# Will this change to a Trainium2 kernel pass its check?

The kernel runs 3 model parts in a row (ast, owsm, falcon3) on the 8 cores of one Trainium2 chip. It is written with Tile and Bass and kept as a source tree under src/, which a build step joins into one file. The check builds it, runs it in the instruction-level simulator with the race detector on, and compares the outputs with a reference. The source before the change passes.

## The change

~~~diff
--- a/src/ast/enter.py
+++ b/src/ast/enter.py
@@ -5,6 +5,8 @@
 BANK = 2
 def clear(k):
     k.pool.wait_ge(k.s.const, 3)
+    k.pool.memset(k.t.k[:], 0.0).then_inc(k.s.const, 1)
+    k.pool.wait_ge(k.s.const, 4)
     for layer in range(cfg.LAYERS):
         mem = k.pool.memset(getattr(k.t, f"a{layer}_o")[64:128, 1::2, :], 0.0)
     mem.then_inc(k.s.const, 1)
--- a/src/ast/layer.py
+++ b/src/ast/layer.py
@@ -6,30 +6,37 @@
 def wait_loads(k, engine, layer, first, count):
     for i in range(cfg.FIRST_LOAD + cfg.LOADS * layer + first, cfg.FIRST_LOAD + cfg.LOADS * layer + first + count):
         engine.wait_ge(k.s.ring[i % RING], 16 * (i // RING + 1))
-def fold_qkv(k, layer, pid):
+def _qkv(k, layer):
     t = k.t
+    at, g = cfg.bias_col(layer, 0), cfg.G_A + 6 * layer
+    return getattr(t, f"a{layer}_qkv"), t.vec0[:, g:g + 6], t.vec0[:, cfg.B_Q + layer:cfg.ROWS:2], t.bias[:, at:at + 3]
+def _up(k, layer):
+    t = k.t
+    at, g, own = cfg.bias_col(layer, 3), cfg.G_M + 6 * layer, cfg.B_UP + 3 * layer
+    return getattr(t, f"a{layer}_up"), t.vec0[:, g:g + 6], t.vec0[:, own:own + 3], t.bias[:, at:at + 3]
+def fold_products(k, layer, banks):
+    t = k.t
+    k.pe.wait_ge(k.s.pick, layer + 1)
+    b = cfg.B_A + 6 * layer
+    fold.products(k, _qkv(k, layer)[0], cfg.TILES, 3, t.vec0b[:, b:b + 6], banks[0])
+    wait_loads(k, k.pe, layer, cfg.UP, 1)
+    b = cfg.B_M + 6 * layer
+    fold.products(k, _up(k, layer)[0], cfg.TILES, 3, t.vec0b[:, b:b + 6], banks[1])
+def fold_finish(k, layer, banks):
+    for i, what in enumerate((_qkv, _up)):
+        w, gain, own, out = what(k, layer)
+        fold.finish(k, w, cfg.TILES, 3, gain, own, out, banks[i], 2 * layer + i)
+def pick(k, layer, pid):
     wait_loads(k, k.dve, layer, cfg.QKV, 3)
     enter.pick(k, layer, pid)
-    k.pe.wait_ge(k.s.pick, layer + 1)
-    at = cfg.bias_col(layer, 0)
-    a, b = cfg.G_A + 6 * layer, cfg.B_A + 6 * layer
-    fold.fold(k, getattr(t, f"a{layer}_qkv"), cfg.TILES, 3, t.vec0[:, a:a + 6], t.vec0b[:, b:b + 6],
-              t.vec0[:, cfg.B_Q + layer:cfg.ROWS:2], t.bias[:, at:at + 3], (3, 5)[layer], 2 * layer)
-def fold_up(k, layer):
-    t = k.t
-    wait_loads(k, k.pe, layer, cfg.UP, 1)
-    at = cfg.bias_col(layer, 3)
-    g, b, own = cfg.G_M + 6 * layer, cfg.B_M + 6 * layer, cfg.B_UP + 3 * layer
-    fold.fold(k, getattr(t, f"a{layer}_up"), cfg.TILES, 3, t.vec0[:, g:g + 6], t.vec0b[:, b:b + 6],
-              t.vec0[:, own:own + 3], t.bias[:, at:at + 3], (3, 5)[layer], 2 * layer + 1)
 def center(k, layer, c, half):
     at = 4 * layer + 2 * half + c + 1
-    norm.center(k, c, cfg.TILES, (4, 5)[c] if half == 0 else (6, 1)[c], 14 * layer + 7 * half, at, at, (0, 2)[half])
+    norm.center(k, c, cfg.TILES, (4, 5)[c] if half == 0 else (6, 1)[c], 14 * layer + 7 * half, at, at)
 def scale(k, layer, c, half):
     t = k.t
     e = cfg.EXCHANGES * layer + 4 * half + c
     norm.scale(k, c, cfg.TILES, (4, 5)[c] if half == 0 else (6, 1)[c], 14 * layer + 7 * half, t.eps[:, 0:1],
-               (t.an0, t.an1)[c], (t.ag0, t.ag1)[c], e, e - 4 if e >= 4 else None, (0, 2)[half])
+               (t.an0, t.an1)[c], (t.ag0, t.ag1)[c], e, e - 4 if e >= 4 else None)
 def carry(k, layer, half):
     at = (cfg.B_O, cfg.B_DOWN)[half] + 6 * layer
     for c in range(2):
@@ -43,33 +50,33 @@
     elif layer == 0:
         k.pe.wait_ge(s.fin, 3)
     project.project(k, c, getattr(t, f"a{layer}_qkv"), (t.ag0, t.ag1)[c], cfg.TILES, ((6, 7, 0), (1, 2, 3))[c], t.bias[:, at:at + 3],
-                    cfg.EXCHANGES * layer + c, 6 * layer, 4 * layer)
+                    cfg.EXCHANGES * layer + c, 6 * layer, 6 * layer)
 def attend(k, layer):
     t, s = k.t, k.s
     e = cfg.EXCHANGES * layer
     at = cfg.bias_col(layer, 2)
-    project.turn_v(k, 4, 4 * layer, layer)
+    project.turn_v(k, 4, 6 * layer, layer)
     mixes = (t.mixs0, t.mixs1)
     def send(c):
         mix = mixes[c][:].rearrange("p (s t) -> p s t", s=8)
         exchange.scatter(k, e + 2 + c, (t.mixg0, t.mixg1)[c][:], mix, "R p S t -> S p R t")
     for i in (2, 3, 6, 7):
         k.act.wait_ge(s.sent[i], 16 * layer)
-    attention.attention(k, t.bias[:, at:at + 1], 10 * layer, 2 * layer + 2, 4 * layer + 4, layer + 1,
+    attention.attention(k, t.bias[:, at:at + 1], 10 * layer, 2 * layer + 2, 6 * layer + 6, layer + 1,
                         lambda i: mixes[i // 3][:, i % 3 * 128:i % 3 * 128 + 128], {3: lambda: send(0), 5: lambda: send(1)},
-                        lambda step: None)
+                        lambda step: warm.warm(k, 7, 4 if step == 1 else 1))
 def mix_out(k, layer, c, tiles):
     t, s = k.t, k.s
     got, width = (t.mixg0, t.mixg1)[c], (48, 32)[c]
     mm = local.product(k, getattr(t, f"a{layer}_o"), got, 8, tiles, width, (7, 0)[c])
     if cfg.TILES - 1 in tiles:
         mm.then_inc(s.acc, 1)
-def between(k, layer):
+def between(k, layer, before, beside):
     s = k.s
     e = cfg.EXCHANGES * layer
     wait_loads(k, k.pe, layer, cfg.O_EVEN, 2)
-    warm.warm(k, 2, 8)
     k.pe.wait_ge(s.mix, 5 * layer + 5)
+    before()
     k.pe.wait_ge(s.arr[e + 2], 16)
     mix_out(k, layer, 0, range(0, 6))
     residual.add(k, 0, cfg.TILES, 7, 4 * layer + 1, 4 * layer + 1)
@@ -80,6 +87,7 @@
     mix_out(k, layer, 1, range(3, 6))
     residual.add(k, 1, cfg.TILES, 0, 4 * layer + 2, 4 * layer + 2)
     center(k, layer, 1, 1)
+    beside()
     scale(k, layer, 1, 1)
     carry(k, layer, 1)
     k.act.preload_act_table(AF.Gelu_apprx_tanh)
@@ -105,7 +113,7 @@
 def close_chunk(k, layer, c):
     mlp.sums(k, c, cfg.TILES, (2, 3)[c], cfg.EXCHANGES * layer + 6 + c)
     residual.add(k, c, cfg.TILES, (2, 3)[c], 4 * layer + 3 + c, 4 * layer + 3 + c)
-def layer(k, n, pid, late, ahead):
+def layer(k, n, late, before, beside, ahead):
     k.pe.wait_ge(k.s.da, 6 * n)
     k.pe.wait_ge(k.s.dd, 6 * n)
     for c in range(2):
@@ -115,13 +123,10 @@
         scale(k, n, c, 0)
     late()
     carry(k, n, 0)
-    if n == 0:
-        fold_qkv(k, 0, pid)
-        fold_up(k, 0)
     for c in range(2):
         project_chunk(k, n, c)
     attend(k, n)
-    between(k, n)
+    between(k, n, before, beside)
     ahead()
     for c in range(2):
         feed_chunk(k, n, c)
--- a/src/common/arena.py
+++ b/src/common/arena.py
@@ -31,7 +31,6 @@
     "ag0": (GATHER, [8, 6, 48], BF16),
     "ag1": (GATHER + 6144, [8, 6, 32], BF16),
     "q": (WORK, [640], BF16),
-    "k": (WORK + 1280, [640], BF16),
     "v": (WORK + 2560, [5, 128], BF16),
     "p": (WORK + 3840, [3, 640], BF16),
     "pt": (WORK + 7680, [3, 640], BF16),
@@ -44,6 +43,7 @@
     "hid": (WORK, [3, 640], BF16),
     "psrc0": (WORK + 3840, [8, 384], BF16),
     "psrc1": (WORK + 9984, [8, 256], BF16),
+    "k": (BRANCH + 20480, [2, 640], BF16),
     "vt": (INBOX, [640], BF16),
     "pdst0": (INBOX, [8, 384], BF16),
     "pdst1": (INBOX + 6144, [8, 256], BF16),
@@ -88,8 +88,8 @@
     "f_src": (BRANCH + 12512, [16, 96], BF16),
     "f_dst": (BRANCH + 15584, [2, 8, 96], BF16),
     "f_fin": (BRANCH + 18656, [2, 96], BF16),
-    "f_row": (BRANCH + 19040, [2, 128], BF16),
-    "f_all": (BRANCH + 19552, [8, 2, 128], BF16),
+    "f_row": (BRANCH + 23040, [2, 128], BF16),
+    "f_all": (BRANCH + 23552, [8, 2, 128], BF16),
     "f_gu0": (W_AST + 22528, [7, 2048], BF16),
     "f_gu1": (W_OWSM, [2, 2048], BF16),
     "f_gu2": (W_OWSM + 26624, [3, 2048], BF16),
--- a/src/common/attention.py
+++ b/src/common/attention.py
@@ -4,12 +4,11 @@
 HALF = 320
 def _scores(k, u, u0, posb):
     t, s = k.t, k.s
-    h = slice(u % 2 * 64, u % 2 * 64 + 64)
-    i = u // 2
+    h, i = u % 2, u // 2
     if u >= 2:
         k.pe.wait_ge(s.m if posb else s.p, u0 + u - 1)
     for half in range(2):
-        mm = k.pe.matmul(t.ps[:, u % 2 * 2 + half, 0:HALF], t.q[h, i * 128:(i + 1) * 128], t.k[h, half * HALF:(half + 1) * HALF],
+        mm = k.pe.matmul(t.ps[:, u % 2 * 2 + half, 0:HALF], t.q[:, i * 128:(i + 1) * 128], t.k[:, h, half * HALF:(half + 1) * HALF],
                          start=True, stop=True)
     mm.then_inc(s.s, 1)
 def _maximum(k, u, u0, posb):
--- a/src/common/fold.py
+++ b/src/common/fold.py
@@ -1,14 +1,13 @@
 from src.common.kit import OP
-def fold(k, w, tiles, parts, gain, bias, own, out, bank, i):
-    s, ps = k.s, k.t.ps
-    if i:
-        k.pe.wait_ge(s.fin, 2 * i - 1)
+def products(k, w, tiles, parts, bias, bank):
     for j in range(parts):
         for f in range(tiles):
-            mm = k.pe.matmul(ps[:, bank, j:j + 1], w[:, f, j * 128:(j + 1) * 128], bias[:, f:f + 1], start=f == 0, stop=f == tiles - 1)
-    mm.then_inc(s.fold, 1)
+            mm = k.pe.matmul(k.t.ps[:, bank, j:j + 1], w[:, f, j * 128:(j + 1) * 128], bias[:, f:f + 1], start=f == 0, stop=f == tiles - 1)
+    mm.then_inc(k.s.fold, 1)
+def finish(k, w, tiles, parts, gain, own, out, bank, i):
+    s = k.s
     k.dve.wait_ge(s.fold, i + 1)
-    k.dve.tensor_tensor(out, ps[:, bank, 0:parts], own, OP.add).then_inc(s.fin, 1)
+    k.dve.tensor_tensor(out, k.t.ps[:, bank, 0:parts], own, OP.add).then_inc(s.fin, 1)
     for f in range(tiles):
         mul = k.dve.tensor_scalar(w[:, f, :], w[:, f, :], gain[:, f:f + 1], None, OP.mult)
     mul.then_inc(s.fin, 1)
--- a/src/common/norm.py
+++ b/src/common/norm.py
@@ -1,7 +1,7 @@
-from src.common import exchange, warm
+from src.common import exchange
 from src.common.kit import AF, OP, WIDTH, bcast, own
 STEPS = 7
-def center(k, c, tiles, bank, n0, x0, r0, spare, src=None):
+def center(k, c, tiles, bank, n0, x0, r0, src=None):
     t, s = k.t, k.s
     w = WIDTH[c]
     total = t.ps[:, bank, 0:w]
@@ -10,7 +10,6 @@
     for f in range(tiles):
         mm = k.pe.matmul(total, t.ones[:], xb[:, f, :], start=f == 0, stop=f == tiles - 1)
     mm.then_inc(s.norm[c], 1)
-    warm.warm(k, spare, 3)
     k.dve.wait_ge(s.res, r0)
     k.dve.wait_ge(s.norm[c], n0 + 1)
     k.dve.scalar_tensor_tensor(d, bcast(total, 1, tiles), -1.0 / (tiles * 128), x, OP.mult, OP.add).then_inc(s.norm[c], 1)
@@ -20,7 +19,7 @@
     x, old = (own(a[:, 0:tiles, :], c) for a in (k.t.x, src or k.t.x))
     k.pool.wait_ge(k.s.norm[c], n0 + 2)
     k.pool.tensor_tensor(x, old, bcast(bias, 2, WIDTH[c]), OP.add).then_inc(k.s.bres, 1)
-def scale(k, c, tiles, bank, n0, eps, n, g, e, before, spare):
+def scale(k, c, tiles, bank, n0, eps, n, g, e, before):
     t, s = k.t, k.s
     w = WIDTH[c]
     total = t.ps[:, bank, 64:64 + w]
@@ -30,7 +29,6 @@
     for f in range(tiles):
         mm = k.pe.matmul(total, t.ones[:], sq[:, f, :], start=f == 0, stop=f == tiles - 1)
     mm.then_inc(s.norm[c], 1)
-    warm.warm(k, spare, 3)
     k.act.wait_ge(s.norm[c], n0 + 4)
     k.act.activation(log, total, AF.Ln, bias=eps, scale=1.0 / (tiles * 128)).then_inc(s.norm[c], 1)
     k.act.wait_ge(s.norm[c], n0 + 5)
--- a/src/common/project.py
+++ b/src/common/project.py
@@ -15,13 +15,15 @@
         q, got = t.q[:].rearrange("p (r t) -> p r t", t=OWN)[:, :, lo:lo + WIDTH[c]], blocks(got[:, ::-1], c)
     k.dve.tensor_scalar(q, got, bias[:, 0:1], 0.125, OP.add, OP.mult).then_inc(s.qin, 1)
     k.act.wait_ge(s.prj, j0 + 3 * c + 2)
-    k.act.activation(spread(t.k[:], c), blocks(t.ps[:, banks[1], 0:COLS[c]], c), AF.Identity, bias=bias[:, 1:2]).then_inc(s.kin, 1)
+    for h in range(2):
+        half = slice(64 * h, 64 * h + 64)
+        k.act.activation(spread(t.k[half, h, :], c), blocks(t.ps[half, banks[1], 0:COLS[c]], c), AF.Identity, bias=bias[half, 1:2]).then_inc(s.kin, 1)
     k.act.wait_ge(s.prj, j0 + 3 * c + 3)
     k.act.activation(spread(t.vt[:], c), blocks(t.ps[:, banks[2], 0:COLS[c]], c), AF.Copy).then_inc(s.kin, 1)
 def turn_v(k, bank, k0, v0):
     t, s = k.t, k.s
     ps = half_words(t, bank)[:, 0:640]
-    k.pe.wait_ge(s.kin, k0 + 4)
+    k.pe.wait_ge(s.kin, k0 + 6)
     for i in range(5):
         mm = k.pe.transpose(ps[:, i * 128:(i + 1) * 128], t.vt[:, i * 128:(i + 1) * 128], t.ident[:])
     mm.then_inc(s.vturn, 1)
--- a/src/owsm/config.py
+++ b/src/owsm/config.py
@@ -12,7 +12,7 @@
 ACC = BRES = 8
 NORM0 = 28
 FOLDS = 4
-PRJ, QIN, KIN, VIN = 12, 4, 8, 2
+PRJ, QIN, KIN, VIN = 12, 4, 12, 2
 UNITS = 20
 UP, DOWN = 12, 24
 
--- a/src/owsm/layer.py
+++ b/src/owsm/layer.py
@@ -16,8 +16,8 @@
 def first_norm(k, c):
     t = k.t
     k.dve.wait_ge(k.s.sent[5], 32)
-    norm.center(k, c, cfg.TILES, (4, 5)[c], cfg.NORM0, 9 + c, 8, 7, t.xb)
-    norm.scale(k, c, cfg.TILES, (4, 5)[c], cfg.NORM0, t.eps[:, 0:1], (t.on0, t.on1)[c], (t.og0, t.og1)[c], cfg.NORM + c, 12 + c, 7)
+    norm.center(k, c, cfg.TILES, (4, 5)[c], cfg.NORM0, 9 + c, 8, t.xb)
+    norm.scale(k, c, cfg.TILES, (4, 5)[c], cfg.NORM0, t.eps[:, 0:1], (t.on0, t.on1)[c], (t.og0, t.og1)[c], cfg.NORM + c, 12 + c)
 def projections(k):
     t, s = k.t, k.s
     for c in range(2):
@@ -49,7 +49,7 @@
             conv.merge_conv(k, 1, 1, 7, 1, ((s.wa, 1),))
     wait_loads(k, k.dve, cfg.POS, 2)
     bias = t.bias[:, cfg.QKV_BIAS + 2:cfg.QKV_BIAS + 3]
-    attention.attention(k, bias, cfg.UNITS, cfg.QIN + 2, cfg.KIN + 4, cfg.VIN + 1,
+    attention.attention(k, bias, cfg.UNITS, cfg.QIN + 2, cfg.KIN + 6, cfg.VIN + 1,
                         lambda i: t.mixs[:, 513 - 128 * i:641 - 128 * i], {5: lambda: att.send(k)}, lambda step: None, t.hank, beside)
 def merge_branches(k):
     t, s = k.t, k.s
@@ -67,8 +67,8 @@
 def second_norm(k, c):
     t = k.t
     merge.add(k, c, cfg.ACC + 1, cfg.BRES + 2)
-    norm.center(k, c, cfg.TILES, (6, 7)[c], cfg.NORM0 + 7, cfg.XB + 1 + c, cfg.RES + 1 + c, 4)
-    norm.scale(k, c, cfg.TILES, (6, 7)[c], cfg.NORM0 + 7, t.eps[:, 0:1], (t.on0, t.on1)[c], (t.og0, t.og1)[c], cfg.NORM_M + c, cfg.NORM + c, 4)
+    norm.center(k, c, cfg.TILES, (6, 7)[c], cfg.NORM0 + 7, cfg.XB + 1 + c, cfg.RES + 1 + c)
+    norm.scale(k, c, cfg.TILES, (6, 7)[c], cfg.NORM0 + 7, t.eps[:, 0:1], (t.on0, t.on1)[c], (t.og0, t.og1)[c], cfg.NORM_M + c, cfg.NORM + c)
 def feed_chunk(k, c):
     t, s = k.t, k.s
     if c == 0:
@@ -110,12 +110,13 @@
 def rest(k):
     t, s = k.t, k.s
     merge_branches(k)
+    setup.fold_products(k, 6, 3)
     for c in range(2):
         second_norm(k, c)
     for c in range(2):
         norm.carry(k, c, cfg.TILES, cfg.NORM0 + 7, t.vec1[:, cfg.B_MDOWN:cfg.B_MDOWN + 8])
     k.act.preload_act_table(AF.Silu)
-    setup.fold_weights(k, 6, 2)
+    setup.fold_finish(k, 6, 3)
     k.pe.wait_ge(s.fin, 13)
     warm.warm(k, 2, 8)
     feed_chunk(k, 0)
--- a/src/owsm/setup.py
+++ b/src/owsm/setup.py
@@ -19,16 +19,21 @@
     for i, at in enumerate((cfg.B_O, cfg.B_O, cfg.B_OUT, cfg.B_OUT)):
         op = k.dve.tensor_scalar(t.bmask[:, i, :], t.vec1[:, at:at + 8], t.edge[:, i % 2:i % 2 + 1], None, OP.mult)
     op.then_inc(k.s.dg, 1)
-def fold_weights(k, which, bank):
+def _parts(k, which):
     t = k.t
-    w, parts, gain, bias, own, out, first, count = {
+    return {
         4: (t.o_qkv, 3, cfg.G_A, cfg.B_A, cfg.B_Q, cfg.QKV_BIAS, cfg.QKV, 3),
         5: (t.o_in, 2, cfg.G_G, cfg.B_G, cfg.B_IN, cfg.IN_BIAS, cfg.IN, 1),
         6: (t.o_mup, 2, cfg.G_M, cfg.B_M, cfg.B_MUP, cfg.MUP_BIAS, cfg.MUP, 1),
     }[which]
+def fold_products(k, which, bank):
+    w, parts, _, bias, _, _, first, count = _parts(k, which)
     wait_loads(k, k.pe, first, count)
-    fold.fold(k, w, cfg.TILES, parts, t.vec1[:, gain:gain + 8], t.vec1b[:, bias:bias + 8], t.vec1[:, own:own + parts],
-              t.bias[:, out:out + parts], bank, which)
+    fold.products(k, w, cfg.TILES, parts, k.t.vec1b[:, bias:bias + 8], bank)
+def fold_finish(k, which, bank):
+    t = k.t
+    w, parts, gain, _, own, out, _, _ = _parts(k, which)
+    fold.finish(k, w, cfg.TILES, parts, t.vec1[:, gain:gain + 8], t.vec1[:, own:own + parts], t.bias[:, out:out + parts], bank, which)
 def diagonals(k):
     t = k.t
     for i in range(40):
--- a/src/schedule.py
+++ b/src/schedule.py
@@ -21,23 +21,27 @@
     k.y0 = nc.dram_tensor("y0_all", [640, 768], BF16)
     k.y1 = nc.dram_tensor("y1_all", [640, 1024], BF16)
     return k
-def prepare_second(k, pid):
-    ast_layer.fold_qkv(k, 1, pid)
-    ast_layer.fold_up(k, 1)
+def columns_of_owsm(k):
+    setup.columns(k, 4, ast_cfg.ROW_LOADS + owsm_cfg.ROW_LOADS, 3)
+def products_of_owsm(k):
+    setup.fold_products(k, 4, 4)
+    setup.fold_products(k, 5, 5)
 def prepare_owsm(k):
-    setup.columns(k, 5, ast_cfg.ROW_LOADS + owsm_cfg.ROW_LOADS, 3)
     setup.masks(k)
-    for i in (4, 5):
-        setup.fold_weights(k, i, 5)
+    setup.fold_finish(k, 4, 4)
+    setup.fold_finish(k, 5, 5)
     setup.diagonals(k)
 def end_section(k, i):
     for engine in (k.pe, k.act, k.dve, k.pool):
         engine.drain().then_inc(k.s.end[i], 1)
-def first_columns(k):
+def first_weights(k, pid):
+    ast_layer.pick(k, 0, pid)
     k.pe.wait_ge(k.s.rows, 16 * ast_cfg.ROW_LOADS)
     vectors.to_columns(k, k.t.rows0, ast_cfg.ROWS, 3, k.t.vec0, k.t.vec0b, 0)
     for engine in (k.pe, k.dve, k.pool):
         engine.wait_ge(k.s.vec, 3)
+    ast_layer.fold_products(k, 0, (3, 1))
+    ast_layer.fold_finish(k, 0, (3, 1))
 def start(k, pid, pid_dve):
     s = k.s
     stream.issue_rows(k, k.act, ast_plan.rows(k, pid))
@@ -46,9 +50,10 @@
     ast_enter.clear(k)
     ast_enter.enter(k)
     for engine in (k.pe, k.act, k.dve, k.pool):
-        engine.wait_ge(s.const, 4)
-    ast_layer.layer(k, 0, pid_dve, lambda: first_columns(k), lambda: prepare_second(k, pid_dve))
-    ast_layer.layer(k, 1, pid_dve, lambda: None, lambda: prepare_owsm(k))
+        engine.wait_ge(s.const, 5)
+    ast_layer.layer(k, 0, lambda: first_weights(k, pid_dve), lambda: ast_layer.pick(k, 1, pid_dve),
+                    lambda: ast_layer.fold_products(k, 1, (4, 5)), lambda: ast_layer.fold_finish(k, 1, (4, 5)))
+    ast_layer.layer(k, 1, lambda: None, lambda: columns_of_owsm(k), lambda: products_of_owsm(k), lambda: prepare_owsm(k))
     owsm_layer.begin(k)
 def gates(k):
     s = k.s
@@ -92,9 +97,9 @@
         every(*small, *heads, *own, *mlp, "vec*", "edge", "bmask", "rows*", "an*", "ag*", "mixs0", "mixs1", "mixg0", "mixg1", "xrow", "stage",
               "yrow", "a0_*", "a1_*", "on*", "og*", "mixs", "bsrc", "diag", "hank", "o_qkv", "o_in", "o_mup", "o_mdown", "o_out", "o_o"),
         every(*small, *heads, "edge", "bmask", "vec2", "yrow", "og*", "mixs", "mixg", "bsrc", "bdst", "cg", "gu", "gated", "pair", "gstat", "sb", "wpair",
-              "hank", "diag", "mdiag", "o_qkv", "o_in", "o_out", "o_merge", "f_gu0") + [k.y0[:, :]],
+              "hank", "diag", "mdiag", "o_qkv", "o_in", "o_out", "o_merge", "f_gu0", "f_gu1") + [k.y0[:, :]],
         every(*small, *own, *mlp, "vec1b", "edge", "bmask", "on*", "og*", "mixg", "pair", "wpair", "mdiag", "o_o", "o_merge", "o_mup", "o_mdown",
-              "f_gu1", "f_gu2", "f_gu3", "f_part", "f_got", "f_tile", "f_y"),
+              "f_gu2", "f_gu3", "f_part", "f_got", "f_tile", "f_y"),
         every("ident", "ones", "vec2", "eps", "ps", "x", "xb", "pdst*", "yrow", "f_y", "f_h", "f_sq", "f_log", "f_rms", "f_gate", "f_act", "f_up", "f_hid",
               "f_gu*", "f_down") + [k.y1[:, :]],
         every("ident", "ps", "f_hid", "f_down", "f_tile", "f_src", "f_dst", "f_fin", "f_row", "f_all"),
--- a/src/traffic.py
+++ b/src/traffic.py
@@ -21,15 +21,16 @@
     sp, s = k.sp, k.s
     loads = owsm_plan.loads(k)
     sp.wait_ge(s.arr[18], 16)
-    nxt = stream.issue(k, loads[10:11], nxt)
+    nxt = stream.issue(k, loads[10:12], nxt)
     sp.wait_ge(s.arr[20], 16)
-    nxt = stream.issue(k, loads[11:12] + f3_plan.gate_up(k, 0, 7), nxt)
+    sp.wait_ge(s.prj, 18)
+    nxt = stream.issue(k, f3_plan.gate_up(k, 0, 9), nxt)
     sp.wait_ge(s.arr[16], 16)
     return nxt
 def rest(k, nxt):
     sp, s = k.sp, k.s
     sp.wait_ge(s.arr[21], 16)
-    nxt = stream.issue(k, f3_plan.gate_up(k, 7, 12), nxt)
+    nxt = stream.issue(k, f3_plan.gate_up(k, 9, 12), nxt)
     sp.wait_ge(s.arr[24], 16)
     return stream.issue(k, f3_plan.gate_up(k, 12, 16), nxt)
 def gates(k, nxt):
~~~

## Review

The diff moves tile k to BRANCH + 20480 with two planes of 640 and shifts f_row and f_all behind it. Which other tiles of src/common/arena.py lie at those bytes, and how large are BRANCH, WORK and INBOX?

~~~text
$ cat -n src/common/arena.py | sed -n '1,80p'
1	from types import SimpleNamespace
2	from src.common.kit import BF16, F32
3	SMALL, OWN_AT, GATHER, WORK, INBOX, BRANCH, W_AST, W_OWSM, SIZE = 0, 4608, 13568, 23808, 38016, 48256, 76128, 128352, 212608
4	PLACES = {
5	    "ident": (0, [128], BF16),
6	    "ones": (256, [128], BF16),
7	    "vec0": (512, [84], F32),
8	    "vec0b": (864, [84], BF16),
9	    "vec1": (1056, [104], F32),
10	    "vec1b": (1472, [104], BF16),
11	    "vec2": (1696, [104], F32),
12	    "bias": (2112, [32], F32),
13	    "edge": (2240, [4], F32),
14	    "eps": (2272, [2], F32),
15	    "rows0": (2304, [128], BF16),
16	    "rows1": (2560, [128], BF16),
17	    "rows2": (2816, [128], BF16),
18	    "nmax": (3072, [4], F32),
19	    "rsum": (3104, [4], F32),
20	    "rinv": (3136, [4], F32),
21	    "lnv": (3168, [88], F32),
22	    "rstd": (3520, [88], F32),
23	    "mixq": (3872, [2, 128], BF16),
24	    "bmask": (4384, [4, 8], F32),
25	    "x": (OWN_AT, [8, 80], F32),
26	    "c": (OWN_AT + 2560, [8, 80], F32),
27	    "sq": (OWN_AT + 5120, [8, 80], BF16),
28	    "xb": (OWN_AT + 6400, [8, 80], BF16),
29	    "an0": (OWN_AT + 7680, [6, 48], BF16),
30	    "an1": (OWN_AT + 8256, [6, 32], BF16),
31	    "ag0": (GATHER, [8, 6, 48], BF16),
32	    "ag1": (GATHER + 6144, [8, 6, 32], BF16),
33	    "q": (WORK, [640], BF16),
34	    "k": (WORK + 1280, [640], BF16),
35	    "v": (WORK + 2560, [5, 128], BF16),
36	    "p": (WORK + 3840, [3, 640], BF16),
37	    "pt": (WORK + 7680, [3, 640], BF16),
38	    "mixs0": (WORK + 11520, [384], BF16),
39	    "mixs1": (WORK + 12288, [256], BF16),
40	    "mixg0": (WORK + 12864, [8, 48], BF16),
41	    "mixg1": (WORK + 13632, [8, 32], BF16),
42	    "mixs": (WORK + 11520, [642], BF16),
43	    "mixg": (WORK + 12864, [8, 82], BF16),
44	    "hid": (WORK, [3, 640], BF16),
45	    "psrc0": (WORK + 3840, [8, 384], BF16),
46	    "psrc1": (WORK + 9984, [8, 256], BF16),
47	    "vt": (INBOX, [640], BF16),
48	    "pdst0": (INBOX, [8, 384], BF16),
49	    "pdst1": (INBOX + 6144, [8, 256], BF16),
50	    "xrow": (BRANCH, [768], BF16),
51	    "stage": (BRANCH + 1536, [6, 3, 192], BF16),
52	    "yrow": (BRANCH + 10464, [1024], BF16),
53	    "on0": (OWN_AT + 7680, [8, 48], BF16),
54	    "on1": (OWN_AT + 8448, [8, 32], BF16),
55	    "og0": (GATHER, [8, 8, 48], BF16),
56	    "og1": (GATHER + 6144, [8, 8, 32], BF16),
57	    "cg": (INBOX + 1280, [8, 86], F32),
58	    "gu": (INBOX + 4032, [8, 86], BF16),
59	    "gated": (INBOX + 5408, [8, 82], BF16),
60	    "pair": (INBOX + 6720, [16, 82], BF16),
61	    "gstat": (INBOX + 9344, [2, 86], F32),
62	    "sb": (BRANCH, [2, 640], F32),
63	    "bsrc": (BRANCH + 5120, [2, 646], BF16),
64	    "bdst": (BRANCH + 7712, [8, 2, 86], BF16),
65	    "hank": (BRANCH + 12512, [2, 1152], BF16),
66	    "wpair": (BRANCH + 25312, [16, 80], BF16),
67	    "diag": (W_AST, [40, 128], BF16),
68	    "mdiag": (W_AST + 10240, [48, 128], BF16),
69	    "o_qkv": (W_OWSM, [8, 384], BF16),
70	    "o_in": (W_OWSM + 6144, [8, 256], BF16),
71	    "o_o": (W_OWSM + 10240, [8, 1024], BF16),
72	    "o_out": (W_OWSM + 26624, [8, 1024], BF16),
73	    "o_merge": (W_OWSM + 43008, [16, 1024], BF16),
74	    "o_mup": (W_OWSM + 75776, [8, 256], BF16),
75	    "o_mdown": (W_OWSM + 79872, [2, 1024], BF16),
76	    "f_part": (BRANCH, [8, 96], BF16),
77	    "f_got": (BRANCH + 1536, [8, 96], BF16),
78	    "f_tile": (BRANCH + 3072, [96], BF16),
79	    "f_y": (GATHER, [8, 96], BF16),
80	    "f_h": (GATHER + 1536, [16, 96], BF16),
~~~

The diff puts k at BRANCH 20480 to 23040 (2560 bytes); the listed hank ends at 17120 and wpair starts at 25312. f_all now ends at 27648 and so meets wpair (25312 to 27872). Which further tiles of src/common/arena.py lie there, and how are tiles made from PLACES?

~~~text
$ cat -n src/common/arena.py | sed -n '80,150p'
80	    "f_h": (GATHER + 1536, [16, 96], BF16),
81	    "f_sq": (GATHER + 4608, [8, 96], BF16),
82	    "f_log": (GATHER + 6144, [96], F32),
83	    "f_rms": (GATHER + 6528, [96], F32),
84	    "f_gate": (BRANCH + 3264, [2, 192], F32),
85	    "f_act": (BRANCH + 4800, [2, 192], F32),
86	    "f_up": (BRANCH + 6336, [2, 192], F32),
87	    "f_hid": (BRANCH + 7872, [8, 96], BF16),
88	    "f_src": (BRANCH + 12512, [16, 96], BF16),
89	    "f_dst": (BRANCH + 15584, [2, 8, 96], BF16),
90	    "f_fin": (BRANCH + 18656, [2, 96], BF16),
91	    "f_row": (BRANCH + 19040, [2, 128], BF16),
92	    "f_all": (BRANCH + 19552, [8, 2, 128], BF16),
93	    "f_gu0": (W_AST + 22528, [7, 2048], BF16),
94	    "f_gu1": (W_OWSM, [2, 2048], BF16),
95	    "f_gu2": (W_OWSM + 26624, [3, 2048], BF16),
96	    "f_gu3": (W_OWSM + 10240, [4, 2048], BF16),
97	    "f_down": (W_OWSM + 43008, [8, 2048], BF16),
98	    "a0_qkv": (W_AST, [6, 384], BF16),
99	    "a0_o": (W_AST + 4608, [8, 768], BF16),
100	    "a0_up": (W_AST + 16896, [6, 384], BF16),
101	    "a0_down": (W_AST + 21504, [3, 768], BF16),
102	    "a1_qkv": (W_AST + 26112, [6, 384], BF16),
103	    "a1_o": (W_AST + 30720, [8, 768], BF16),
104	    "a1_up": (W_AST + 43008, [6, 384], BF16),
105	    "a1_down": (W_AST + 47616, [3, 768], BF16),
106	}
107	def place(nc):
108	    nc.alloc_sbuf_tensor("slab", [128, SIZE // 2], BF16)
109	    start = nc.sbuf_base - SIZE
110	    t = SimpleNamespace()
111	    for name, (offset, shape, dtype) in PLACES.items():
112	        setattr(t, name, nc.alloc_sbuf_tensor_at(name, [128, *shape], dtype, offset=start + offset))
113	    t.ps = nc.alloc_psum_tensor("banks", [128, 8, 512], F32)
114	    return t
115	def half_words(t, bank):
116	    return t.ps[:, bank, :].bitcast(BF16)
117	def touched(t, *names):
118	    hit = lambda name: any(name == x or x.endswith("*") and name.startswith(x[:-1]) for x in names)
119	    return [x[:] for name, x in vars(t).items() if hit(name)]
~~~

Lines 80 to 106 show at the new k only f_all (line 92, BRANCH 19552 to 23648), which the diff moves behind it; f_gu1 covers W_OWSM 0 to 8192, thus o_qkv and half of o_in. The diff issues gate_up 7 and 8 earlier, and loads[11] too. In src/traffic.py, what stands ahead of these on sp, and which semaphore values gate them?

~~~text
$ cat -n src/traffic.py | sed -n '1,60p'
1	from src.ast import plan as ast_plan
2	from src.common import stream
3	from src.falcon3 import plan as f3_plan
4	from src.owsm import plan as owsm_plan
5	def ast(k, pid):
6	    sp, s = k.sp, k.s
7	    first, second, owsm = ast_plan.loads(k, 0), ast_plan.loads(k, 1), owsm_plan.loads(k)
8	    nxt = stream.issue(k, ast_plan.x_load(k) + first[0:4], 0)
9	    sp.wait_ge(s.arr[1], 16)
10	    nxt = stream.issue(k, first[4:7], nxt)
11	    sp.wait_ge(s.pick, 1)
12	    nxt = stream.issue(k, second[0:6], nxt)
13	    sp.wait_ge(s.arr[5], 16)
14	    nxt = stream.issue(k, second[6:7] + owsm[0:4], nxt)
15	    sp.wait_ge(s.arr[9], 16)
16	    stream.issue_rows(k, sp, owsm_plan.rows(k, pid))
17	    nxt = stream.issue(k, owsm[4:9], nxt)
18	    sp.wait_ge(s.arr[13], 16)
19	    return stream.issue(k, owsm[9:10], nxt)
20	def branches(k, nxt):
21	    sp, s = k.sp, k.s
22	    loads = owsm_plan.loads(k)
23	    sp.wait_ge(s.arr[18], 16)
24	    nxt = stream.issue(k, loads[10:11], nxt)
25	    sp.wait_ge(s.arr[20], 16)
26	    nxt = stream.issue(k, loads[11:12] + f3_plan.gate_up(k, 0, 7), nxt)
27	    sp.wait_ge(s.arr[16], 16)
28	    return nxt
29	def rest(k, nxt):
30	    sp, s = k.sp, k.s
31	    sp.wait_ge(s.arr[21], 16)
32	    nxt = stream.issue(k, f3_plan.gate_up(k, 7, 12), nxt)
33	    sp.wait_ge(s.arr[24], 16)
34	    return stream.issue(k, f3_plan.gate_up(k, 12, 16), nxt)
35	def gates(k, nxt):
36	    k.sp.wait_ge(k.s.arr[29], 16)
37	    stream.issue(k, f3_plan.down(k), nxt)
38	    k.sp.wait_ge(k.s.arr[27], 16)
~~~

The diff puts a prj wait of 18 ahead of the early load into o_qkv and half of o_in, and calls setup.fold_products with bank 3 in rest. In src/owsm/layer.py, who reads o_qkv and o_in, and in which order against the projections?

~~~text
$ cat -n src/owsm/layer.py | sed -n '1,80p'
1	from src.common import attention, mlp, norm, outlet, project, residual, warm
2	from src.common.kit import AF, EXP_SET, OP, own
3	from src.falcon3 import enter as f3
4	from src.owsm import att, branch, conv, merge, setup
5	from src.owsm import config as cfg
6	from src.owsm.setup import wait_loads
7	def enter(k, c, bank, sums_exchange):
8	    t, s = k.t, k.s
9	    mlp.sums(k, c, 6, bank, sums_exchange)
10	    k.dve.wait_ge(s.bres, 7 + c)
11	    k.dve.wait_ge(s.acc, 7 + c)
12	    w = (48, 32)[c]
13	    got = t.ps[:, bank, 0:6 * w].rearrange("p (f t) -> p f t", t=w)
14	    k.dve.tensor_tensor(own(t.xb[:, 0:6, :], c), got, own(t.x[:, 0:6, :], c), OP.add)
15	    k.dve.tensor_tensor(own(t.xb[:, 6:8, :], c), got[:, 0:2, :], own(t.x[:, 0:2, :], c), OP.add).then_inc(s.xb, 1)
16	def first_norm(k, c):
17	    t = k.t
18	    k.dve.wait_ge(k.s.sent[5], 32)
19	    norm.center(k, c, cfg.TILES, (4, 5)[c], cfg.NORM0, 9 + c, 8, 7, t.xb)
20	    norm.scale(k, c, cfg.TILES, (4, 5)[c], cfg.NORM0, t.eps[:, 0:1], (t.on0, t.on1)[c], (t.og0, t.og1)[c], cfg.NORM + c, 12 + c, 7)
21	def projections(k):
22	    t, s = k.t, k.s
23	    for c in range(2):
24	        branch.inputs(k, c)
25	    k.act.preload_act_table_set(EXP_SET)
26	    branch.send(k)
27	    for c in range(2):
28	        if c:
29	            k.pe.wait_ge(s.gelu, 2)
30	        project.project(k, c, t.o_qkv, (t.og0, t.og1)[c], cfg.TILES, ((0, 1, 2), (5, 6, 7))[c], t.bias[:, cfg.QKV_BIAS:cfg.QKV_BIAS + 3],
31	                        cfg.NORM + c, cfg.PRJ, cfg.KIN, True)
32	def attend(k):
33	    t, s = k.t, k.s
34	    project.turn_v(k, 7, cfg.KIN, cfg.VIN)
35	    k.pe.wait_ge(s.gelu, 4)
36	    def beside(step):
37	        if step == 1:
38	            branch.center(k)
39	        if step == 2:
40	            branch.scale(k)
41	        if step in (5, 6):
42	            conv.convolve(k, step - 5)
43	        if step in (8, 9):
44	            wait_loads(k, k.pe, cfg.OUT, 1)
45	            conv.output(k, step - 8)
46	        if step == 11:
47	            conv.merge_conv(k, 1, 0, 7, 0, ((s.loc, 2), (s.dg, 3)))
48	        if step == 12:
49	            conv.merge_conv(k, 1, 1, 7, 1, ((s.wa, 1),))
50	    wait_loads(k, k.dve, cfg.POS, 2)
51	    bias = t.bias[:, cfg.QKV_BIAS + 2:cfg.QKV_BIAS + 3]
52	    attention.attention(k, bias, cfg.UNITS, cfg.QIN + 2, cfg.KIN + 4, cfg.VIN + 1,
53	                        lambda i: t.mixs[:, 513 - 128 * i:641 - 128 * i], {5: lambda: att.send(k)}, lambda step: None, t.hank, beside)
54	def merge_branches(k):
55	    t, s = k.t, k.s
56	    wait_loads(k, k.pe, cfg.MERGE, 2)
57	    k.pe.wait_ge(s.mix, cfg.UNITS // 2 + 5)
58	    k.pe.wait_ge(s.wa, 2)
59	    merge.product(k, 1)
60	    wait_loads(k, k.pe, cfg.O, 1)
61	    for r in range(2):
62	        att.output(k, r)
63	    for r in range(2):
64	        conv.merge_conv(k, 0, r, (4, 5)[r], 2 + r, ((s.att, r + 1),))
65	    k.pe.wait_ge(s.wa, 4)
66	    merge.product(k, 0)
67	def second_norm(k, c):
68	    t = k.t
69	    merge.add(k, c, cfg.ACC + 1, cfg.BRES + 2)
70	    norm.center(k, c, cfg.TILES, (6, 7)[c], cfg.NORM0 + 7, cfg.XB + 1 + c, cfg.RES + 1 + c, 4)
71	    norm.scale(k, c, cfg.TILES, (6, 7)[c], cfg.NORM0 + 7, t.eps[:, 0:1], (t.on0, t.on1)[c], (t.og0, t.og1)[c], cfg.NORM_M + c, cfg.NORM + c, 4)
72	def feed_chunk(k, c):
73	    t, s = k.t, k.s
74	    if c == 0:
75	        k.pe.wait_ge(s.fin, 14)
76	        wait_loads(k, k.pe, cfg.MDOWN, 1)
77	    mlp.up(k, c, t.o_mup, (t.og0, t.og1)[c], cfg.TILES, cfg.HIDDEN, AF.Silu, t.bias[:, cfg.MUP_BIAS:cfg.MUP_BIAS + 2], cfg.NORM_M + c, cfg.UP + 2 * c)
78	    if c == 0:
79	        k.pe.wait_ge(s.norm[1], cfg.NORM0 + 14)
80	        for engine in (k.act, k.dve):
~~~

prj 18 ends the second owsm projection, after branch.inputs, so the early load looks ordered against o_qkv; o_in still needs branch.inputs. For the fold banks 3, 1, 4, 5 in src/ast/layer.py, which waits stand between products, finish, project_chunk and feed_chunk?

~~~text
$ cat -n src/ast/layer.py | sed -n '33,112p'
33	def carry(k, layer, half):
34	    at = (cfg.B_O, cfg.B_DOWN)[half] + 6 * layer
35	    for c in range(2):
36	        norm.carry(k, c, cfg.TILES, 14 * layer + 7 * half, k.t.vec0[:, at:at + 6])
37	def project_chunk(k, layer, c):
38	    t, s = k.t, k.s
39	    at = cfg.bias_col(layer, 0)
40	    if c == 0:
41	        k.pe.wait_ge(s.fin, 4 * layer + 2)
42	        warm.warm(k, 6, 6)
43	    elif layer == 0:
44	        k.pe.wait_ge(s.fin, 3)
45	    project.project(k, c, getattr(t, f"a{layer}_qkv"), (t.ag0, t.ag1)[c], cfg.TILES, ((6, 7, 0), (1, 2, 3))[c], t.bias[:, at:at + 3],
46	                    cfg.EXCHANGES * layer + c, 6 * layer, 4 * layer)
47	def attend(k, layer):
48	    t, s = k.t, k.s
49	    e = cfg.EXCHANGES * layer
50	    at = cfg.bias_col(layer, 2)
51	    project.turn_v(k, 4, 4 * layer, layer)
52	    mixes = (t.mixs0, t.mixs1)
53	    def send(c):
54	        mix = mixes[c][:].rearrange("p (s t) -> p s t", s=8)
55	        exchange.scatter(k, e + 2 + c, (t.mixg0, t.mixg1)[c][:], mix, "R p S t -> S p R t")
56	    for i in (2, 3, 6, 7):
57	        k.act.wait_ge(s.sent[i], 16 * layer)
58	    attention.attention(k, t.bias[:, at:at + 1], 10 * layer, 2 * layer + 2, 4 * layer + 4, layer + 1,
59	                        lambda i: mixes[i // 3][:, i % 3 * 128:i % 3 * 128 + 128], {3: lambda: send(0), 5: lambda: send(1)},
60	                        lambda step: None)
61	def mix_out(k, layer, c, tiles):
62	    t, s = k.t, k.s
63	    got, width = (t.mixg0, t.mixg1)[c], (48, 32)[c]
64	    mm = local.product(k, getattr(t, f"a{layer}_o"), got, 8, tiles, width, (7, 0)[c])
65	    if cfg.TILES - 1 in tiles:
66	        mm.then_inc(s.acc, 1)
67	def between(k, layer):
68	    s = k.s
69	    e = cfg.EXCHANGES * layer
70	    wait_loads(k, k.pe, layer, cfg.O_EVEN, 2)
71	    warm.warm(k, 2, 8)
72	    k.pe.wait_ge(s.mix, 5 * layer + 5)
73	    k.pe.wait_ge(s.arr[e + 2], 16)
74	    mix_out(k, layer, 0, range(0, 6))
75	    residual.add(k, 0, cfg.TILES, 7, 4 * layer + 1, 4 * layer + 1)
76	    center(k, layer, 0, 1)
77	    k.pe.wait_ge(s.arr[e + 3], 16)
78	    mix_out(k, layer, 1, range(0, 3))
79	    scale(k, layer, 0, 1)
80	    mix_out(k, layer, 1, range(3, 6))
81	    residual.add(k, 1, cfg.TILES, 0, 4 * layer + 2, 4 * layer + 2)
82	    center(k, layer, 1, 1)
83	    scale(k, layer, 1, 1)
84	    carry(k, layer, 1)
85	    k.act.preload_act_table(AF.Gelu_apprx_tanh)
86	def feed_chunk(k, layer, c):
87	    t, s = k.t, k.s
88	    at = cfg.bias_col(layer, 3)
89	    if c == 0:
90	        k.pe.wait_ge(s.fin, 4 * layer + 4)
91	        warm.warm(k, 2, 6)
92	    mlp.up(k, c, getattr(t, f"a{layer}_up"), (t.ag0, t.ag1)[c], cfg.TILES, cfg.HIDDEN, AF.Gelu_apprx_tanh, t.bias[:, at:at + 3],
93	           cfg.EXCHANGES * layer + 4 + c, 6 * layer + 3 * c)
94	    if c == 0:
95	        wait_loads(k, k.pe, layer, cfg.DOWN, 1)
96	        k.pe.wait_ge(s.norm[1], 14 * layer + 14)
97	        k.pe.wait_ge(s.fin, (7, 11)[layer])
98	        for engine in (k.act, k.dve):
99	            engine.wait_ge(s.sent[2], 16 * layer + 16)
100	            engine.wait_ge(s.sent[3], 16 * layer + 16)
101	    else:
102	        k.act.preload_act_table_set(EXP_SET)
103	    mlp.down(k, c, getattr(t, f"a{layer}_down"), cfg.TILES, cfg.HIDDEN, 6 * layer + 3 * c + 3, 12 * layer)
104	    mlp.send(k, c, cfg.TILES, 12 * layer, cfg.EXCHANGES * layer + 6 + c)
105	def close_chunk(k, layer, c):
106	    mlp.sums(k, c, cfg.TILES, (2, 3)[c], cfg.EXCHANGES * layer + 6 + c)
107	    residual.add(k, c, cfg.TILES, (2, 3)[c], 4 * layer + 3 + c, 4 * layer + 3 + c)
108	def layer(k, n, pid, late, ahead):
109	    k.pe.wait_ge(k.s.da, 6 * n)
110	    k.pe.wait_ge(k.s.dd, 6 * n)
111	    for c in range(2):
112	        if n:
~~~

feed_chunk runs after ahead, and ahead holds the DVE reads of banks 4 and 5 in the new order. The diff's close_chunk and feed path go through src/common/mlp.py: into which banks does its up step write, and what does PE wait for before it?

~~~text
$ cat -n src/common/mlp.py | sed -n '1,50p'
1	from src.common import exchange
2	from src.common.kit import AF, COLS, FIRST, WIDTH, blocks
3	UP = (2, 3, 4)
4	RING = (5, 6, 7, 0, 1)
5	def up(k, c, w, g, tiles, hidden, func, bias, e, u0):
6	    t, s = k.t, k.s
7	    k.pe.wait_ge(s.arr[e], 16)
8	    for h in range(hidden):
9	        for f in range(tiles):
10	            mm = k.pe.matmul(t.ps[:, UP[h], 0:COLS[c]], w[:, f, h * 128:(h + 1) * 128], g[:, :, f, :], start=f == 0, stop=f == tiles - 1)
11	        mm.then_inc(s.up, 1)
12	    for h in range(hidden):
13	        k.act.wait_ge(s.up, u0 + h + 1)
14	        k.act.activation(t.hid[:, h, FIRST[c]:FIRST[c] + COLS[c]], t.ps[:, UP[h], 0:COLS[c]], func, bias=bias[:, h:h + 1]).then_inc(s.act, 1)
15	def down(k, c, w, tiles, hidden, a0, d0):
16	    t, s = k.t, k.s
17	    width = tiles * WIDTH[c]
18	    src = (t.psrc0, t.psrc1)[c][:, :, 0:width]
19	    k.pe.wait_ge(s.act, a0)
20	    for f in range(tiles):
21	        d = c * tiles + f
22	        bank = RING[d % 5]
23	        if d >= 5:
24	            k.pe.wait_ge(s.dd if (d - 5) % 2 else s.da, d0 // 2 + (d - 5) // 2 + 1)
25	        for h in range(hidden):
26	            mm = k.pe.matmul(t.ps[:, bank, 0:COLS[c]], w[:, h, f * 128:(f + 1) * 128], t.hid[:, h, FIRST[c]:FIRST[c] + COLS[c]],
27	                             start=h == 0, stop=h == hidden - 1)
28	        mm.then_inc(s.down, 1)
29	        out = src[:, :, f * WIDTH[c]:(f + 1) * WIDTH[c]]
30	        got = blocks(t.ps[:, bank, 0:COLS[c]], c)
31	        if d % 2:
32	            k.dve.wait_ge(s.down, d0 + d + 1)
33	            k.dve.tensor_copy(out=out, in_=got).then_inc(s.dd, 1)
34	        else:
35	            k.act.wait_ge(s.down, d0 + d + 1)
36	            k.act.activation(out, got, AF.Copy).then_inc(s.da, 1)
37	def send(k, c, tiles, d0, e):
38	    t, s = k.t, k.s
39	    width = tiles * WIDTH[c]
40	    d = (c + 1) * tiles
41	    k.pool.wait_ge(s.da, d0 // 2 + (d + 1) // 2)
42	    k.pool.wait_ge(s.dd, d0 // 2 + d // 2)
43	    exchange.scatter(k, e, (t.pdst0, t.pdst1)[c][:, :, 0:width], (t.psrc0, t.psrc1)[c][:, :, 0:width], "R p S c -> S p R c")
44	def sums(k, c, tiles, bank, e):
45	    t, s = k.t, k.s
46	    width = tiles * WIDTH[c]
47	    k.pe.wait_ge(s.arr[e], 16)
48	    for r in range(8):
49	        mm = k.pe.matmul(t.ps[:, bank, 0:width], t.ident[:], (t.pdst0, t.pdst1)[c][:, r, 0:width], start=r == 0, stop=r == 7)
50	    mm.then_inc(s.acc, 1)
~~~

UP is banks 2, 3, 4, and feed_chunk waits only fin 4 (layer 0) or 8 (layer 1) and arr[e] before up; fin 7 or 11 comes after it. Which engine and wait end norm.scale in src/common/norm.py?

~~~text
$ cat -n src/common/norm.py | sed -n '1,55p'
1	from src.common import exchange, warm
2	from src.common.kit import AF, OP, WIDTH, bcast, own
3	STEPS = 7
4	def center(k, c, tiles, bank, n0, x0, r0, spare, src=None):
5	    t, s = k.t, k.s
6	    w = WIDTH[c]
7	    total = t.ps[:, bank, 0:w]
8	    x, d, sq, xb = (own(a[:, 0:tiles, :], c) for a in (src or t.x, t.c, t.sq, t.xb))
9	    k.pe.wait_ge(s.xb, x0)
10	    for f in range(tiles):
11	        mm = k.pe.matmul(total, t.ones[:], xb[:, f, :], start=f == 0, stop=f == tiles - 1)
12	    mm.then_inc(s.norm[c], 1)
13	    warm.warm(k, spare, 3)
14	    k.dve.wait_ge(s.res, r0)
15	    k.dve.wait_ge(s.norm[c], n0 + 1)
16	    k.dve.scalar_tensor_tensor(d, bcast(total, 1, tiles), -1.0 / (tiles * 128), x, OP.mult, OP.add).then_inc(s.norm[c], 1)
17	    k.act.wait_ge(s.norm[c], n0 + 2)
18	    k.act.activation(sq, d, AF.Square).then_inc(s.norm[c], 1)
19	def carry(k, c, tiles, n0, bias, src=None):
20	    x, old = (own(a[:, 0:tiles, :], c) for a in (k.t.x, src or k.t.x))
21	    k.pool.wait_ge(k.s.norm[c], n0 + 2)
22	    k.pool.tensor_tensor(x, old, bcast(bias, 2, WIDTH[c]), OP.add).then_inc(k.s.bres, 1)
23	def scale(k, c, tiles, bank, n0, eps, n, g, e, before, spare):
24	    t, s = k.t, k.s
25	    w = WIDTH[c]
26	    total = t.ps[:, bank, 64:64 + w]
27	    d, sq = (own(a[:, 0:tiles, :], c) for a in (t.c, t.sq))
28	    log, rstd = t.lnv[:, c * 48:c * 48 + w], t.rstd[:, c * 48:c * 48 + w]
29	    k.pe.wait_ge(s.norm[c], n0 + 3)
30	    for f in range(tiles):
31	        mm = k.pe.matmul(total, t.ones[:], sq[:, f, :], start=f == 0, stop=f == tiles - 1)
32	    mm.then_inc(s.norm[c], 1)
33	    warm.warm(k, spare, 3)
34	    k.act.wait_ge(s.norm[c], n0 + 4)
35	    k.act.activation(log, total, AF.Ln, bias=eps, scale=1.0 / (tiles * 128)).then_inc(s.norm[c], 1)
36	    k.act.wait_ge(s.norm[c], n0 + 5)
37	    k.act.activation(rstd, log, AF.Exp, scale=-0.5).then_inc(s.norm[c], 1)
38	    k.dve.wait_ge(s.norm[c], n0 + 6)
39	    if before is not None:
40	        k.dve.wait_ge(s.sent[before % 8], 16 * (before // 8 + 1))
41	    k.dve.tensor_tensor(n[:], d, bcast(rstd, 1, tiles), OP.mult).then_inc(s.norm[c], 1)
42	    k.pool.wait_ge(s.norm[c], n0 + STEPS)
43	    exchange.gather(k, e, g[:].rearrange("p r f t -> p r (f t)"), n[:].rearrange("p f t -> p (f t)"), "R p c -> S p R c")
~~~

The load order is open: fold_products for layer 1 and for OWSM now waits on loads in front of scale(1,1), which feeds arr[5] and arr[13]. Which load indices do QKV, IN, UP and O_EVEN carry, and where is RING set?

~~~text
$ grep -rnE '^(QKV|IN|UP|DOWN|O_EVEN|RING|FIRST_LOAD|LOADS|EXCHANGES|ROW_LOADS|POS|MERGE|O|OUT|MUP|MDOWN|HIDDEN|TILES|COLS|WIDTH|B_|G_)[A-Z_, ]*=' src
src/common/kit.py:5:OWN = 80
src/common/kit.py:6:WIDTH = (48, 32)
src/common/kit.py:8:COLS = (384, 256)
src/common/stream.py:1:RING = 12
src/common/mlp.py:3:UP = (2, 3, 4)
src/common/mlp.py:4:RING = (5, 6, 7, 0, 1)
src/owsm/config.py:1:TILES = 8
src/owsm/config.py:2:HIDDEN = 2
src/owsm/config.py:3:G_A, B_A, B_O, G_G, B_G, G_S, B_S, B_OUT, B_MERGE, G_M, B_M, B_MDOWN = range(0, 96, 8)
src/owsm/config.py:6:ROW_LOADS = 12 + 2 + 3 + 2 + 1 + 1
src/owsm/config.py:7:QKV_BIAS, IN_BIAS, MUP_BIAS = 12, 15, 17
src/owsm/config.py:8:FIRST_LOAD = 15
src/owsm/config.py:9:QKV, IN, POS, MUP, MDOWN, OUT, O, MERGE, LOADS = 0, 3, 4, 6, 7, 8, 9, 10, 12
src/owsm/config.py:17:UP, DOWN = 12, 24
src/ast/config.py:2:TILES = 6
src/ast/config.py:3:HIDDEN = 3
src/ast/config.py:4:EXCHANGES = 8
src/ast/config.py:5:G_A, B_A, B_O, G_M, B_M, B_DOWN, B_UP, B_Q, ROWS = 0, 12, 24, 36, 48, 60, 72, 78, 84
src/ast/config.py:6:ROW_LOADS = 13
src/ast/config.py:7:QKV, UP, O_EVEN, O_ODD, DOWN, LOADS = 0, 3, 4, 5, 6, 7
src/ast/config.py:8:FIRST_LOAD = 1
src/falcon3/config.py:2:TILES = 16
src/falcon3/config.py:4:FIRST_LOAD = 27
src/falcon3/config.py:6:DOWN = 2 * len(PARTS)
~~~

Which lines of src/ wait on or increment fin, fold, pick, kin, prj and const, so that any wait on fin 5 or 9 before the bank 4 write would be visible?

~~~text
$ grep -rnE 's\.(fin|fold|pick|kin|prj|const)\b' src
src/traffic.py:11:    sp.wait_ge(s.pick, 1)
src/schedule.py:49:        engine.wait_ge(s.const, 4)
src/common/project.py:10:        mm.then_inc(s.prj, 1)
src/common/project.py:11:    k.dve.wait_ge(s.prj, j0 + 3 * c + 1)
src/common/project.py:17:    k.act.wait_ge(s.prj, j0 + 3 * c + 2)
src/common/project.py:18:    k.act.activation(spread(t.k[:], c), blocks(t.ps[:, banks[1], 0:COLS[c]], c), AF.Identity, bias=bias[:, 1:2]).then_inc(s.kin, 1)
src/common/project.py:19:    k.act.wait_ge(s.prj, j0 + 3 * c + 3)
src/common/project.py:20:    k.act.activation(spread(t.vt[:], c), blocks(t.ps[:, banks[2], 0:COLS[c]], c), AF.Copy).then_inc(s.kin, 1)
src/common/project.py:24:    k.pe.wait_ge(s.kin, k0 + 4)
src/common/consts.py:4:    pool.memset(t.ones[:], 1.0).then_inc(s.const, 1)
src/common/consts.py:5:    pool.wait_ge(s.const, 1)
src/common/consts.py:6:    pool.affine_select(t.ident[:], t.ones[:], [[-1, 128]], OP.is_equal, 0.0, base=0, channel_multiplier=1).then_inc(s.const, 1)
src/common/consts.py:8:    pool.memset(t.eps[:, 1:2], 1e-6).then_inc(s.const, 1)
src/common/fold.py:5:        k.pe.wait_ge(s.fin, 2 * i - 1)
src/common/fold.py:9:    mm.then_inc(s.fold, 1)
src/common/fold.py:10:    k.dve.wait_ge(s.fold, i + 1)
src/common/fold.py:11:    k.dve.tensor_tensor(out, ps[:, bank, 0:parts], own, OP.add).then_inc(s.fin, 1)
src/common/fold.py:14:    mul.then_inc(s.fin, 1)
src/common/attention.py:83:    k.pe.wait_ge(s.kin, k0)
src/owsm/layer.py:75:        k.pe.wait_ge(s.fin, 14)
src/owsm/layer.py:102:    k.pe.wait_ge(s.fin, 12)
src/owsm/layer.py:119:    k.pe.wait_ge(s.fin, 13)
src/ast/layer.py:13:    k.pe.wait_ge(k.s.pick, layer + 1)
src/ast/layer.py:41:        k.pe.wait_ge(s.fin, 4 * layer + 2)
src/ast/layer.py:44:        k.pe.wait_ge(s.fin, 3)
src/ast/layer.py:90:        k.pe.wait_ge(s.fin, 4 * layer + 4)
src/ast/layer.py:97:        k.pe.wait_ge(s.fin, (7, 11)[layer])
src/ast/enter.py:7:    k.pool.wait_ge(k.s.const, 3)
src/ast/enter.py:10:    mem.then_inc(k.s.const, 1)
src/ast/enter.py:14:    k.pe.wait_ge(s.const, 2)
src/ast/enter.py:27:    k.dve.tensor_copy(out=w[:, :, :, 64:128], in_=t.stage[:, :, :, 64:128]).then_inc(s.pick, 1)
~~~

The finish follows DVE's last multiply of scale(1,1) and of the listed fin waits fold.py:5 covers 5 (i = 3) and 9 (i = 5) before up, and the diff removes it; UP is load 3 and IN load 3, issued before arr[5] and arr[13], so no load cycle. In src/common/attention.py, which banks are used while the diff warms bank 7?

~~~text
$ cat -n src/common/attention.py | sed -n '1,80p'
1	from src.common.arena import half_words
2	from src.common.kit import AF, AX, OP
3	UNITS = 10
4	HALF = 320
5	def _scores(k, u, u0, posb):
6	    t, s = k.t, k.s
7	    h = slice(u % 2 * 64, u % 2 * 64 + 64)
8	    i = u // 2
9	    if u >= 2:
10	        k.pe.wait_ge(s.m if posb else s.p, u0 + u - 1)
11	    for half in range(2):
12	        mm = k.pe.matmul(t.ps[:, u % 2 * 2 + half, 0:HALF], t.q[h, i * 128:(i + 1) * 128], t.k[h, half * HALF:(half + 1) * HALF],
13	                         start=True, stop=True)
14	    mm.then_inc(s.s, 1)
15	def _maximum(k, u, u0, posb):
16	    t, s = k.t, k.s
17	    k.dve.wait_ge(s.s, u0 + u + 1)
18	    if posb:
19	        if u >= 2:
20	            k.dve.wait_ge(s.p, u0 + u - 1)
21	        two = lambda ap: ap.rearrange("p (a b) -> p a b", a=2)
22	        k.dve.tensor_tensor_reduce(two(t.sb[:, u % 2, :]), t.ps[:, u % 2 * 2:u % 2 * 2 + 2, 0:HALF], two(posb[:, u % 2, u // 2 * 128:u // 2 * 128 + 640]), -1.0, 3.0e38,
23	                                   OP.add, OP.min, t.nmax[:, u % 4:u % 4 + 1]).then_inc(s.m, 1)
24	        return
25	    k.dve.tensor_reduce(t.nmax[:, u % 4:u % 4 + 1], t.ps[:, u % 2 * 2:u % 2 * 2 + 2, 0:HALF], AX.XY, OP.max, negate=True).then_inc(s.m, 1)
26	def _exp(k, u, u0, posb):
27	    t, s = k.t, k.s
28	    k.act.wait_ge(s.m, u0 + u + 1)
29	    if u >= 3:
30	        k.act.wait_ge(s.t, u0 + u - 2)
31	    if posb:
32	        out, got, sign = t.p[:, u % 3, :], t.sb[:, u % 2, :], -1.0
33	    else:
34	        out, got, sign = t.p[:, u % 3, :].rearrange("p (a b) -> p a b", a=2), t.ps[:, u % 2 * 2:u % 2 * 2 + 2, 0:HALF], 1.0
35	    k.act.activation(out, got, AF.Exp, bias=t.nmax[:, u % 4:u % 4 + 1], scale=sign, accum_out=t.rsum[:, u % 4:u % 4 + 1]).then_inc(s.p, 1)
36	def _turn(k, u, u0):
37	    t, s = k.t, k.s
38	    if u >= 2:
39	        k.pe.wait_ge(s.d, u0 + u - 1)
40	    k.pe.wait_ge(s.p, u0 + u + 1)
41	    for j in range(5):
42	        mm = k.pe.transpose(half_words(t, 4 + u % 2)[:, j * 128:(j + 1) * 128], t.p[:, u % 3, j * 128:(j + 1) * 128], t.ident[:])
43	    mm.then_inc(s.t, 1)
44	def _copy(k, u, u0):
45	    t, s = k.t, k.s
46	    src = half_words(t, 4 + u % 2)[:, 0:640]
47	    if u % 2:
48	        k.dve.wait_ge(s.t, u0 + u + 1)
49	        k.dve.tensor_copy(out=t.pt[:, u % 3, :], in_=src).then_inc(s.ed, 1)
50	    else:
51	        k.act.wait_ge(s.t, u0 + u + 1)
52	        k.act.activation(t.pt[:, u % 3, :], src, AF.Copy).then_inc(s.ea, 1)
53	def _mix(k, u, u0):
54	    t, s = k.t, k.s
55	    k.pe.wait_ge(s.ed if u % 2 else s.ea, u0 // 2 + u // 2 + 1)
56	    for j in range(5):
57	        mm = k.pe.matmul(t.ps[:, 4 + u % 2, 320:384], t.pt[:, u % 3, j * 128:(j + 1) * 128], t.v[:, j, u % 2 * 64:u % 2 * 64 + 64],
58	                         start=j == 0, stop=j == 4)
59	    mm.then_inc(s.o, 1)
60	def _inverse(k, u, u0):
61	    t, s = k.t, k.s
62	    k.dve.wait_ge(s.p, u0 + u + 1)
63	    k.dve.reciprocal(t.rinv[:, u % 4:u % 4 + 1], t.rsum[:, u % 4:u % 4 + 1]).then_inc(s.r, 1)
64	def _divide(k, u, u0):
65	    t, s = k.t, k.s
66	    k.dve.wait_ge(s.r, u0 + u + 1)
67	    k.dve.wait_ge(s.o, u0 + u + 1)
68	    k.dve.tensor_scalar(t.mixq[:, u // 2 % 2, u % 2 * 64:u % 2 * 64 + 64], t.ps[:, 4 + u % 2, 320:384], t.rinv[:, u % 4:u % 4 + 1], None,
69	                        OP.mult).then_inc(s.d, 1)
70	def _features(k, i, u0):
71	    t, s = k.t, k.s
72	    k.pe.wait_ge(s.d, u0 + 2 * i + 2)
73	    k.pe.wait_ge(s.mix, u0 // 2 + i)
74	    k.pe.transpose(half_words(t, 6)[:, 0:128], t.mixq[:, i % 2, :], t.ident[:]).then_inc(s.tt, 1)
75	def _out(k, i, u0, bias, out, reverse):
76	    s = k.s
77	    got = half_words(k.t, 6)[:, 0:128]
78	    k.act.wait_ge(s.tt, u0 // 2 + i + 1)
79	    k.act.activation(out(i), got[:, ::-1] if reverse else got, AF.Identity, bias=bias).then_inc(s.mix, 1)
80	def attention(k, bias, u0, q0, k0, v0, out, sends, idle, posb=None, extra=None):
~~~

The fold before second_norm writes bank 3 while merge_branches runs ahead of it on PE. Which lines of src/owsm place PSUM banks?

~~~text
$ grep -rnE 'ps\[|bank|half_words' src/owsm
src/owsm/att.py:12:    ps = t.ps[:, BANKS[r], 0:4 * WIDE].rearrange("p (f t) -> p f t", t=WIDE)
src/owsm/att.py:15:    k.dve.tensor_tensor(out[:, :, 1:81], ps[:, :, 1:81], bcast(own, 2, 80), OP.add)
src/owsm/att.py:17:        op = k.dve.scalar_tensor_tensor(out[:, :, col], ps[:, :, col], t.edge[:, i:i + 1], t.bmask[:, i, 4 * r:4 * r + 4], OP.mult, OP.add)
src/owsm/layer.py:7:def enter(k, c, bank, sums_exchange):
src/owsm/layer.py:9:    mlp.sums(k, c, 6, bank, sums_exchange)
src/owsm/layer.py:13:    got = t.ps[:, bank, 0:6 * w].rearrange("p (f t) -> p f t", t=w)
src/owsm/layer.py:20:    norm.scale(k, c, cfg.TILES, (4, 5)[c], cfg.NORM0, t.eps[:, 0:1], (t.on0, t.on1)[c], (t.og0, t.og1)[c], cfg.NORM + c, 12 + c, 7)
src/owsm/layer.py:71:    norm.scale(k, c, cfg.TILES, (6, 7)[c], cfg.NORM0 + 7, t.eps[:, 0:1], (t.on0, t.on1)[c], (t.og0, t.og1)[c], cfg.NORM_M + c, cfg.NORM + c, 4)
src/owsm/setup.py:8:def columns(k, bank, row_loads, v0):
src/owsm/setup.py:11:    v1 = vectors.to_columns(k, t.rows1, cfg.ROWS1, bank, t.vec1, t.vec1b, v0)
src/owsm/setup.py:13:    v2 = vectors.to_columns(k, t.rows2, cfg.ROWS2, bank, t.vec2, None, v1)
src/owsm/setup.py:22:def fold_weights(k, which, bank):
src/owsm/setup.py:31:              t.bias[:, out:out + parts], bank, which)
src/owsm/merge.py:5:    for bank in BANKS:
src/owsm/merge.py:7:            at = (4 * bank + f) * 128
src/owsm/merge.py:9:                mm = k.pe.matmul(t.ps[:, bank, f * 80:f * 80 + 80], t.o_merge[:, i, at:at + 128], t.wpair[:, i, :],
src/owsm/merge.py:18:        for bank in BANKS:
src/owsm/merge.py:19:            got = own(t.ps[:, bank, 0:320].rearrange("p (f t) -> p f t", t=80), c)
src/owsm/merge.py:20:            tiles = slice(4 * bank, 4 * bank + 4)
src/owsm/conv.py:16:            mm = k.pe.matmul(t.ps[:, BANK, at:at + WIDE], t.diag[:, j * 8 + f, :], t.gu[:, f, j:j + WIDE], start=j == 0, stop=j == 4)
src/owsm/conv.py:21:def _tiles(t, bank, width):
src/owsm/conv.py:22:    return t.ps[:, bank, 0:4 * width].rearrange("p (f t) -> p f t", t=width)
src/owsm/conv.py:31:    k.dve.tensor_tensor(out[:, :, 1:81], ps[:, :, 1:81], bcast(own, 2, 80), OP.add)
src/owsm/conv.py:33:        op = k.dve.scalar_tensor_tensor(out[:, :, col], ps[:, :, col], t.edge[:, i:i + 1], t.bmask[:, 2 + i, 4 * r:4 * r + 4], OP.mult, OP.add)
src/owsm/conv.py:35:def merge_conv(k, half, r, bank, m0, ready):
src/owsm/conv.py:41:        out = t.ps[:, bank, (f - lo) * 80:(f - lo) * 80 + 80]
src/owsm/conv.py:47:    k.act.copy(t.wpair[:, lo:lo + 4, :], _tiles(t, bank, 80)).then_inc(s.wa, 1)
src/owsm/branch.py:8:    banks, g = ((6, 7), (3, 4))[c], (t.og0, t.og1)[c]
src/owsm/branch.py:12:            mm = k.pe.matmul(t.ps[:, banks[j], 0:COLS[c]], t.o_in[:, f, j * 128:(j + 1) * 128], g[:, :, f, :],
src/owsm/branch.py:17:        k.act.activation(spread(t.bsrc[:, j, 3:643], c), blocks(t.ps[:, banks[j], 0:COLS[c]], c), AF.Gelu_apprx_tanh,
src/owsm/branch.py:29:    total = t.ps[:, BANK, 0:WIDE]
src/owsm/branch.py:41:    total = t.ps[:, BANK, 128:128 + WIDE]
src/owsm/branch.py:47:    k.act.activation(t.gstat[:, 0, :], total, AF.Ln, bias=t.eps[:, 0:1], scale=1.0 / 1024).then_inc(s.gs, 1)
~~~

In src/schedule.py, what stands between the old sections for tiles such as k and f_gu1, and is the new k covered by the lists that the diff edits?

~~~text
$ cat -n src/schedule.py | sed -n '24,103p'
24	def prepare_second(k, pid):
25	    ast_layer.fold_qkv(k, 1, pid)
26	    ast_layer.fold_up(k, 1)
27	def prepare_owsm(k):
28	    setup.columns(k, 5, ast_cfg.ROW_LOADS + owsm_cfg.ROW_LOADS, 3)
29	    setup.masks(k)
30	    for i in (4, 5):
31	        setup.fold_weights(k, i, 5)
32	    setup.diagonals(k)
33	def end_section(k, i):
34	    for engine in (k.pe, k.act, k.dve, k.pool):
35	        engine.drain().then_inc(k.s.end[i], 1)
36	def first_columns(k):
37	    k.pe.wait_ge(k.s.rows, 16 * ast_cfg.ROW_LOADS)
38	    vectors.to_columns(k, k.t.rows0, ast_cfg.ROWS, 3, k.t.vec0, k.t.vec0b, 0)
39	    for engine in (k.pe, k.dve, k.pool):
40	        engine.wait_ge(k.s.vec, 3)
41	def start(k, pid, pid_dve):
42	    s = k.s
43	    stream.issue_rows(k, k.act, ast_plan.rows(k, pid))
44	    k.act.preload_act_table_set(EXP_SET)
45	    consts.write(k)
46	    ast_enter.clear(k)
47	    ast_enter.enter(k)
48	    for engine in (k.pe, k.act, k.dve, k.pool):
49	        engine.wait_ge(s.const, 4)
50	    ast_layer.layer(k, 0, pid_dve, lambda: first_columns(k), lambda: prepare_second(k, pid_dve))
51	    ast_layer.layer(k, 1, pid_dve, lambda: None, lambda: prepare_owsm(k))
52	    owsm_layer.begin(k)
53	def gates(k):
54	    s = k.s
55	    k.pe.wait_ge(s.da, owsm_cfg.DOWN // 2 + 8)
56	    k.pe.wait_ge(s.dd, owsm_cfg.DOWN // 2 + 8)
57	    warm.warm(k, 0, 8)
58	    f3_enter.gain(k)
59	    f3_gates.product(k, 0)
60	    f3_enter.factor(k)
61	    k.act.preload_act_table(AF.Silu)
62	    f3_gates.product(k, 1)
63	    f3_gates.hidden(k, 0)
64	    for c in range(2):
65	        owsm_layer.close_chunk(k, c)
66	    f3_gates.product(k, 2)
67	    f3_gates.hidden(k, 1)
68	    owsm_layer.output(k)
69	    f3_gates.product(k, 3)
70	    f3_gates.hidden(k, 2)
71	    f3_gates.hidden(k, 3)
72	def finish(k):
73	    s = k.s
74	    for half in range(2):
75	        f3_down.partial(k, half)
76	    for half in range(2):
77	        f3_down.finish(k, half)
78	    for i in range(8):
79	        k.pool.wait_ge(s.sent[i], (64, 80, 64, 48, 64, 64, 48, 64)[i])
80	    k.pool.wait_ge(s.out, 32)
81	def store(k, out, rows):
82	    k.tc.no_sync_barrier()
83	    k.sp.dma_start(out=out, in_=rows, max_dma_last_dim=2048)
84	    k.tc.no_sync_barrier()
85	def sections(k):
86	    every = lambda *names: arena.touched(k.t, *names)
87	    small = ("ident", "ones", "bias", "eps", "ps", "vec1")
88	    heads = ("nmax", "rsum", "rinv", "mixq", "q", "k", "v", "vt", "p", "pt")
89	    own = ("x", "c", "sq", "xb", "lnv", "rstd")
90	    mlp = ("hid", "psrc*", "pdst*")
91	    return (
92	        every(*small, *heads, *own, *mlp, "vec*", "edge", "bmask", "rows*", "an*", "ag*", "mixs0", "mixs1", "mixg0", "mixg1", "xrow", "stage",
93	              "yrow", "a0_*", "a1_*", "on*", "og*", "mixs", "bsrc", "diag", "hank", "o_qkv", "o_in", "o_mup", "o_mdown", "o_out", "o_o"),
94	        every(*small, *heads, "edge", "bmask", "vec2", "yrow", "og*", "mixs", "mixg", "bsrc", "bdst", "cg", "gu", "gated", "pair", "gstat", "sb", "wpair",
95	              "hank", "diag", "mdiag", "o_qkv", "o_in", "o_out", "o_merge", "f_gu0") + [k.y0[:, :]],
96	        every(*small, *own, *mlp, "vec1b", "edge", "bmask", "on*", "og*", "mixg", "pair", "wpair", "mdiag", "o_o", "o_merge", "o_mup", "o_mdown",
97	              "f_gu1", "f_gu2", "f_gu3", "f_part", "f_got", "f_tile", "f_y"),
98	        every("ident", "ones", "vec2", "eps", "ps", "x", "xb", "pdst*", "yrow", "f_y", "f_h", "f_sq", "f_log", "f_rms", "f_gate", "f_act", "f_up", "f_hid",
99	              "f_gu*", "f_down") + [k.y1[:, :]],
100	        every("ident", "ps", "f_hid", "f_down", "f_tile", "f_src", "f_dst", "f_fin", "f_row", "f_all"),
101	    )
102	def run(tc, ins, outs):
103	    k = kernel_state(tc, ins, outs)
~~~

Attention touches banks 0 to 3, 4, 5 and 6 in lines 1 to 79, so warm on bank 7 meets none of them. conv.merge_conv and merge sit in src/owsm, but the BANKS value of merge.py was not printed, so bank 3 in rest stays open. Does the check report the unguarded bank 4?

## Verdict

1. The change splits fold into PE products and DVE finish. For layer 1, products write banks 4 and 5 inside between (beside, ahead of scale(1,1)); finish reads them in ahead, after DVE's last multiply of scale(1,1) (norm.py:41).
2. Before, fold i (i > 0) waited fin 2i-1 on PE, and layer 1's folds and OWSM folds 4 and 5 used bank 5, outside mlp UP = (2, 3, 4). Fold 3's wait for fin 5 also put PE behind the first read.
3. Now feed_chunk of layer 0 waits fin 4 (layer.py:90), met once folds 0 and 1 are finished, and arr[4], chunk 0's exchange. mlp.up then writes bank 4, columns 0:384 (mlp.py:10). DVE's read of bank 4, columns 0:3, raises fin to 5. The wait for fin 7 (layer.py:97) comes after up. Nothing orders read and write. Layer 1 repeats it: fin 8 against 9, fin 11 after up. Bank 5 is safe: down starts after fin 7 or 11.
4. Closed: k at BRANCH 20480 to 23040 meets no listed tile of those sections; UP and IN are load 3, issued before arr[5] and arr[13], so no load cycle; prj 18 ends the OWSM projections, after branch.inputs, before f_gu1 overwrites o_qkv and half of o_in; warm's bank 7 is absent from attention.py:1-79.
5. Open, weighed lower: bank 3 in rest, vec waits inside setup.columns. The bank 4 race decides.

Forecast: data race.

## The check

~~~text
tile_stack_ast_owsm_falcon3.py: 36 modules, 1504 lines
E   concourse.bass_interp.WorkerRaceCondition: Worker process crashed during simulation: 2 (exit code 1), 3 (exit code 1)
E   Worker 2 raised bass_rust.PsumBankConflict: PSUM bank conflict (core 1): PE WRITE(banks) and the earlier DVE READ(banks) both use PSUM bank 4, partitions 0-31, and nothing orders them: the earlier instruction is DVE instruction #74 and engine PE is only synchronized with DVE instructions through #72. Two engines may not access one 2048-byte PSUM bank within the same 32-partition quadrant at the same time, reads included and whether or not their bytes overlap (here partitions 0-127 on DVE and 0-127 on PE): the bank is one single-ported RAM per partition and the hardware does not arbitrate. On trn2 the NEFF runs to completion and NRT reports TRAINIUM_NC_ERROR_TYPE_PSUM_COLLISION (NRT_EXEC_COMPLETED_WITH_ERR, code 1004), a colliding read can return corrupted data and a colliding Activation or DVE write is mostly dropped; measured for every pairing of a PE write, an Activation read or write and a DVE read or write in one block, clean across quadrants and across banks. Order the two with a semaphore wait, or put them on different banks. (neuron-cc's scheduler fences such pairs, in a p
E   Prior Instruction I-1040 : DVE TensorTensor wait:S[fold]>=3 out=[dt.float32@timed_kernel/bias_101_set+6:[[32, 128], [1, 3]]] in=[dt.float32@banks_set+2048:[[4096, 128], [1, 3]], dt.float32@timed_kernel/vec0_96_set+79:[[84, 128], [2, 3]]] op=AluOpType.add  update:S[fin]++1 layer=timed_kernel
E   Current Instruction I-1075 :  PE Matmult out=[dt.float32@banks_set+2048:[[4096, 128], [1, 384]]] in=[dt.bfloat16@timed_kernel/ag0_120_set:[[2304, 128], [288, 8], [1, 48]], dt.bfloat16@timed_kernel/a0_up_189_set+256:[[2304, 128], [1, 128]]] start_tensor_calc=True stop_tensor_calc=False tile_size=(128, 128) tile_position=(0, 0)  layer=timed_kernel
E   Prior READ AP: PhysicalAccessPattern(ap=[[4096, 128], [1, 3]], offset=2048, dtype=dt.float32, dynamic_ap_info=None, memref='banks', memsetref='banks_set', shape_register=None, bass_ap=None)
E   Current WRITE AP: PhysicalAccessPattern(ap=[[4096, 128], [1, 384]], offset=2048, dtype=dt.float32, dynamic_ap_info=None, memref='banks', memsetref='banks_set', shape_register=None, bass_ap=None)
E   Prior Instruction Traceback:
E     File "test_sim_stack_ast_owsm_falcon3.py", line 1161, in test_tile_stack_ast_owsm_falcon3
E       _rtest()
E     File "test_sim_stack_ast_owsm_falcon3.py", line 867, in test_tile_stack_ast_owsm_falcon3
E       _ret = tile_stack_ast_owsm_falcon3_kernel(tc, ins, outs)
E     File "src/main.py:8, in tile_stack_ast_owsm_falcon3_kernel
E       schedule__run(tc, ins, outs)
E     File "src/schedule.py:114, in schedule__run
E       schedule__start(k, pid, pid_dve)
E     File "src/schedule.py:54, in schedule__start
E       ast_layer__layer(k, 0, lambda: schedule__first_weights(k, pid_dve), lambda: ast_layer__pick(k, 1, pid_dve),
E     File "src/ast/layer.py:130, in ast_layer__layer
E       ahead()
E     File "src/schedule.py:55, in <lambda>
E       lambda: ast_layer__fold_products(k, 1, (4, 5)), lambda: ast_layer__fold_finish(k, 1, (4, 5)))
E     File "src/ast/layer.py:28, in ast_layer__fold_finish
E       common_fold__finish(k, w, ast_config__TILES, 3, gain, own, out, banks[i], 2 * layer + i)
E     File "src/common/fold.py:10, in common_fold__finish
E       k.dve.tensor_tensor(out, k.t.ps[:, bank, 0:parts], own, common_kit__OP.add).then_inc(s.fin, 1)
E   Current Instruction Traceback:
E     File "test_sim_stack_ast_owsm_falcon3.py", line 1161, in test_tile_stack_ast_owsm_falcon3
E       _rtest()
E     File "test_sim_stack_ast_owsm_falcon3.py", line 867, in test_tile_stack_ast_owsm_falcon3
E       _ret = tile_stack_ast_owsm_falcon3_kernel(tc, ins, outs)
E     File "src/main.py:8, in tile_stack_ast_owsm_falcon3_kernel
E       schedule__run(tc, ins, outs)
E     File "src/schedule.py:114, in schedule__run
E       schedule__start(k, pid, pid_dve)
E     File "src/schedule.py:54, in schedule__start
E       ast_layer__layer(k, 0, lambda: schedule__first_weights(k, pid_dve), lambda: ast_layer__pick(k, 1, pid_dve),
E     File "src/ast/layer.py:132, in ast_layer__layer
E       ast_layer__feed_chunk(k, n, c)
E     File "src/ast/layer.py:100, in ast_layer__feed_chunk
E       common_mlp__up(k, c, getattr(t, f"a{layer}_up"), (t.ag0, t.ag1)[c], ast_config__TILES, ast_config__HIDDEN, common_kit__AF.Gelu_apprx_tanh, t.bias[:, at:at + 3],
E     File "src/common/mlp.py:10, in common_mlp__up
E       mm = k.pe.matmul(t.ps[:, common_mlp__UP[h], 0:common_kit__COLS[c]], w[:, f, h * 128:(h + 1) * 128], g[:, :, f, :], start=f == 0, stop=f == tiles - 1)
E   (The other workers' errors are in this exception's `raised`, and on stderr.)
1 failed
~~~

## Finding the cause

The check reports PE's up writing bank 4 with DVE's finish read of bank 4 unordered, as the lines of mlp.py and layer.py showed. Bank 7 is one that mlp.down uses after the fin 7 or 11 wait. Does src/common/residual.py let bank 7's last reader finish before the products would be written?

~~~text
$ cat -n src/common/residual.py | sed -n '1,30p'
1	from src.common.kit import OP, WIDTH, own
2	def add(k, c, tiles, bank, a0, b0):
3	    t, s = k.t, k.s
4	    x, xb = own(t.x[:, 0:tiles, :], c), own(t.xb[:, 0:tiles, :], c)
5	    k.dve.wait_ge(s.bres, b0)
6	    k.dve.wait_ge(s.acc, a0)
7	    got = t.ps[:, bank, 0:tiles * WIDTH[c]].rearrange("p (f t) -> p f t", t=WIDTH[c])
8	    k.dve.tensor_tensor(xb, got, x, OP.add).then_inc(s.xb, 1)
9	    k.dve.tensor_tensor(x, got, x, OP.add).then_inc(s.res, 1)
~~~

Bank 4 is also handed to setup.columns in layer 1 by the diff. Does src/common/vectors.py make PE wait for the reads of that bank before products or up write again?

~~~text
$ cat -n src/common/vectors.py | sed -n '1,40p'
1	from src.common.arena import half_words
2	from src.common.kit import AF
3	def to_columns(k, rows, count, bank, out, out_b, v0):
4	    t, s = k.t, k.s
5	    ps = half_words(t, bank)[:, 0:count]
6	    k.pe.transpose(ps, rows[0:count, :], t.ident[0:count, 0:count]).then_inc(s.vec, 1)
7	    k.act.wait_ge(s.vec, v0 + 1)
8	    k.act.activation(out[:, 0:count], ps, AF.Copy).then_inc(s.vec, 1)
9	    if out_b is None:
10	        return v0 + 2
11	    k.dve.wait_ge(s.vec, v0 + 2)
12	    k.dve.tensor_copy(out=out_b[:, 0:count], in_=ps).then_inc(s.vec, 1)
13	    return v0 + 3
~~~

In src/owsm/setup.py, after columns and before fold_products, which engines wait for vec?

~~~text
$ cat -n src/owsm/setup.py | sed -n '1,45p'
1	from src.common import fold, vectors
2	from src.common.kit import OP
3	from src.common.stream import RING
4	from src.owsm import config as cfg
5	def wait_loads(k, engine, first, count):
6	    for i in range(cfg.FIRST_LOAD + first, cfg.FIRST_LOAD + first + count):
7	        engine.wait_ge(k.s.ring[i % RING], 16 * (i // RING + 1))
8	def columns(k, bank, row_loads, v0):
9	    t, s = k.t, k.s
10	    k.pe.wait_ge(s.rows, 16 * row_loads)
11	    v1 = vectors.to_columns(k, t.rows1, cfg.ROWS1, bank, t.vec1, t.vec1b, v0)
12	    k.pe.wait_ge(s.vec, v1)
13	    v2 = vectors.to_columns(k, t.rows2, cfg.ROWS2, bank, t.vec2, None, v1)
14	    for engine in (k.pe, k.dve, k.pool):
15	        engine.wait_ge(s.vec, v2)
16	    return v2
17	def masks(k):
18	    t = k.t
19	    for i, at in enumerate((cfg.B_O, cfg.B_O, cfg.B_OUT, cfg.B_OUT)):
20	        op = k.dve.tensor_scalar(t.bmask[:, i, :], t.vec1[:, at:at + 8], t.edge[:, i % 2:i % 2 + 1], None, OP.mult)
21	    op.then_inc(k.s.dg, 1)
22	def _parts(k, which):
23	    t = k.t
24	    return {
25	        4: (t.o_qkv, 3, cfg.G_A, cfg.B_A, cfg.B_Q, cfg.QKV_BIAS, cfg.QKV, 3),
26	        5: (t.o_in, 2, cfg.G_G, cfg.B_G, cfg.B_IN, cfg.IN_BIAS, cfg.IN, 1),
27	        6: (t.o_mup, 2, cfg.G_M, cfg.B_M, cfg.B_MUP, cfg.MUP_BIAS, cfg.MUP, 1),
28	    }[which]
29	def fold_products(k, which, bank):
30	    w, parts, _, bias, _, _, first, count = _parts(k, which)
31	    wait_loads(k, k.pe, first, count)
32	    fold.products(k, w, cfg.TILES, parts, k.t.vec1b[:, bias:bias + 8], bank)
33	def fold_finish(k, which, bank):
34	    t = k.t
35	    w, parts, gain, _, own, out, _, _ = _parts(k, which)
36	    fold.finish(k, w, cfg.TILES, parts, t.vec1[:, gain:gain + 8], t.vec1[:, own:own + parts], t.bias[:, out:out + parts], bank, which)
37	def diagonals(k):
38	    t = k.t
39	    for i in range(40):
40	        op = k.dve.tensor_scalar(t.diag[:, i, :], t.ident[:], t.vec2[:, cfg.TAPS + i:cfg.TAPS + i + 1], None, OP.mult)
41	    op.then_inc(k.s.dg, 1)
42	def merge_diagonals(k):
43	    t = k.t
44	    for i in range(48):
45	        op = k.dve.tensor_scalar(t.mdiag[:, i, :], t.ident[:], t.vec2[:, cfg.MERGE_TAPS + i:cfg.MERGE_TAPS + i + 1], None, OP.mult)
~~~

The traceback names layer.py lines 130 and 132. In the changed src/ast/layer.py, does PE wait on both norm chains between mix_out's bank 7 and beside?

~~~text
$ cat -n src/ast/layer.py | sed -n '74,140p'
74	def between(k, layer, before, beside):
75	    s = k.s
76	    e = cfg.EXCHANGES * layer
77	    wait_loads(k, k.pe, layer, cfg.O_EVEN, 2)
78	    k.pe.wait_ge(s.mix, 5 * layer + 5)
79	    before()
80	    k.pe.wait_ge(s.arr[e + 2], 16)
81	    mix_out(k, layer, 0, range(0, 6))
82	    residual.add(k, 0, cfg.TILES, 7, 4 * layer + 1, 4 * layer + 1)
83	    center(k, layer, 0, 1)
84	    k.pe.wait_ge(s.arr[e + 3], 16)
85	    mix_out(k, layer, 1, range(0, 3))
86	    scale(k, layer, 0, 1)
87	    mix_out(k, layer, 1, range(3, 6))
88	    residual.add(k, 1, cfg.TILES, 0, 4 * layer + 2, 4 * layer + 2)
89	    center(k, layer, 1, 1)
90	    beside()
91	    scale(k, layer, 1, 1)
92	    carry(k, layer, 1)
93	    k.act.preload_act_table(AF.Gelu_apprx_tanh)
94	def feed_chunk(k, layer, c):
95	    t, s = k.t, k.s
96	    at = cfg.bias_col(layer, 3)
97	    if c == 0:
98	        k.pe.wait_ge(s.fin, 4 * layer + 4)
99	        warm.warm(k, 2, 6)
100	    mlp.up(k, c, getattr(t, f"a{layer}_up"), (t.ag0, t.ag1)[c], cfg.TILES, cfg.HIDDEN, AF.Gelu_apprx_tanh, t.bias[:, at:at + 3],
101	           cfg.EXCHANGES * layer + 4 + c, 6 * layer + 3 * c)
102	    if c == 0:
103	        wait_loads(k, k.pe, layer, cfg.DOWN, 1)
104	        k.pe.wait_ge(s.norm[1], 14 * layer + 14)
105	        k.pe.wait_ge(s.fin, (7, 11)[layer])
106	        for engine in (k.act, k.dve):
107	            engine.wait_ge(s.sent[2], 16 * layer + 16)
108	            engine.wait_ge(s.sent[3], 16 * layer + 16)
109	    else:
110	        k.act.preload_act_table_set(EXP_SET)
111	    mlp.down(k, c, getattr(t, f"a{layer}_down"), cfg.TILES, cfg.HIDDEN, 6 * layer + 3 * c + 3, 12 * layer)
112	    mlp.send(k, c, cfg.TILES, 12 * layer, cfg.EXCHANGES * layer + 6 + c)
113	def close_chunk(k, layer, c):
114	    mlp.sums(k, c, cfg.TILES, (2, 3)[c], cfg.EXCHANGES * layer + 6 + c)
115	    residual.add(k, c, cfg.TILES, (2, 3)[c], 4 * layer + 3 + c, 4 * layer + 3 + c)
116	def layer(k, n, late, before, beside, ahead):
117	    k.pe.wait_ge(k.s.da, 6 * n)
118	    k.pe.wait_ge(k.s.dd, 6 * n)
119	    for c in range(2):
120	        if n:
121	            close_chunk(k, n - 1, c)
122	        center(k, n, c, 0)
123	        scale(k, n, c, 0)
124	    late()
125	    carry(k, n, 0)
126	    for c in range(2):
127	        project_chunk(k, n, c)
128	    attend(k, n)
129	    between(k, n, before, beside)
130	    ahead()
131	    for c in range(2):
132	        feed_chunk(k, n, c)
~~~

The merge banks were left open for bank 3 in rest. Which banks do the BANK and BANKS constants of src/ name, and where do warm calls write?

~~~text
$ grep -rnE 'BANKS? =|warm\.warm\(|def warm' src
src/schedule.py:62:    warm.warm(k, 0, 8)
src/common/warm.py:2:def warm(k, bank, count):
src/owsm/att.py:5:BANKS = (2, 3)
src/owsm/layer.py:104:    warm.warm(k, 6, 8)
src/owsm/layer.py:121:    warm.warm(k, 2, 8)
src/owsm/merge.py:2:BANKS = (0, 1)
src/owsm/conv.py:4:BANK = 7
src/owsm/branch.py:4:BANK = 7
src/ast/layer.py:49:        warm.warm(k, 6, 6)
src/ast/layer.py:67:                        lambda step: warm.warm(k, 7, 4 if step == 1 else 1))
src/ast/layer.py:99:        warm.warm(k, 2, 6)
src/ast/enter.py:5:BANK = 2
src/falcon3/gates.py:7:BANKS = ((0, 1), (5, 6))
src/falcon3/down.py:7:BANKS = (0, 1, 5, 6)
src/falcon3/enter.py:6:BANK = 4
~~~

residual.py reads bank 7 in lines 8 and 9 before res; center waits res, and PE follows through norm n0+3 in scale(0,1), ahead of beside. Vec waits in setup.columns cover its use of bank 4, and merge uses banks 0 and 1. Does moving the bank 4 products to bank 7 clear the conflict?

The message names PE's write in mlp.up (src/common/mlp.py:10) and DVE's earlier read in fold.finish (src/common/fold.py:10), both on bank 4, core 1. The change put the layer 1 qkv products into bank 4 from beside, in src/schedule.py's lambdas with (4, 5), and their read into ahead, after DVE's work for scale(1,1). The read raises fin to 5. In feed_chunk, PE waits fin 4 for layer 0, then up's third part (UP[2] = 4) is written after arr[4] alone; the fin 7 wait stands after up. The OWSM pair repeats it in layer 1: fin 8 is waited, the bank 4 read raises fin to 9, and fin 11 is waited after up.

~~~diff
--- a/src/schedule.py
+++ b/src/schedule.py
@@ -24,11 +24,11 @@
 def columns_of_owsm(k):
     setup.columns(k, 4, ast_cfg.ROW_LOADS + owsm_cfg.ROW_LOADS, 3)
 def products_of_owsm(k):
-    setup.fold_products(k, 4, 4)
+    setup.fold_products(k, 4, 7)
     setup.fold_products(k, 5, 5)
 def prepare_owsm(k):
     setup.masks(k)
-    setup.fold_finish(k, 4, 4)
+    setup.fold_finish(k, 4, 7)
     setup.fold_finish(k, 5, 5)
     setup.diagonals(k)
 def end_section(k, i):
@@ -52,7 +52,7 @@
     for engine in (k.pe, k.act, k.dve, k.pool):
         engine.wait_ge(s.const, 5)
     ast_layer.layer(k, 0, lambda: first_weights(k, pid_dve), lambda: ast_layer.pick(k, 1, pid_dve),
-                    lambda: ast_layer.fold_products(k, 1, (4, 5)), lambda: ast_layer.fold_finish(k, 1, (4, 5)))
+                    lambda: ast_layer.fold_products(k, 1, (7, 5)), lambda: ast_layer.fold_finish(k, 1, (7, 5)))
     ast_layer.layer(k, 1, lambda: None, lambda: columns_of_owsm(k), lambda: products_of_owsm(k), lambda: prepare_owsm(k))
     owsm_layer.begin(k)
 def gates(k):
~~~

The check likely passes. Bank 7 is outside UP, and mlp.down, which writes banks 5 and 7, starts after fin 7 in layer 0 and fin 11 in layer 1, so both finish reads precede it. The products stay ahead of scale(1,1), as the change intended.

~~~text
tile_stack_ast_owsm_falcon3.py: 36 modules, 1504 lines
Relative error of output 0 in the simulator: 4.131e-03
Relative error of output 1 in the simulator: 5.190e-03
Relative error of output 2 in the simulator: 6.160e-03
1 passed
~~~

The fix was run again with one part left out at a time (lines of the changed kernel):
- src/schedule.py:27: needed; without it: E   AssertionError: relative error 6.041572e-01 > 2e-2 in output 1
- src/schedule.py:31: needed; without it: E   concourse.bass_interp.WorkerRaceCondition: Worker process crashed during simulation: 2 (exit code 1), 3 (exit code 1), 6 (exit code 1), 8 (exit code 1)
- src/schedule.py:55: needed; without it: E   concourse.bass_interp.WorkerRaceCondition: Worker process crashed during simulation: 1 (exit code 1), 2 (exit code 1), 6 (exit code 1), 8 (exit code 1)

## Why

In layer 0, the change writes layer 1's qkv fold products to PSUM bank 4 in beside; fold.finish reads them on DVE in ahead, raising fin to 5. Before mlp.up writes bank 4, PE waits for fin 4 and arr[4]; the fin 7 wait comes later. The first run reports this PE write and DVE read as unordered; with folds 2 and 4 on bank 7 the check passed. OWSM fold 4 has the same gap in layer 1, fin 8 against 9, but no printed run isolates it: the run without line 31 reads bank 4 with products in bank 7.

For folds 2 to 5, DVE reads of banks 5 and 7, which mlp.down writes after fin 7 or 11, held, while a bank 4 read, with up's write ahead of that wait, failed.

Read before the verdict: src/common/arena.py:1-80, src/common/arena.py:80-150, src/traffic.py:1-60, src/owsm/layer.py:1-80, src/ast/layer.py:33-112, src/common/mlp.py:1-50, src/common/norm.py:1-55, src/common/attention.py:1-80, src/schedule.py:24-103.
